# Will this change to a Trainium2 kernel pass its check?

The kernel runs 3 model parts in a row (swinl, vae, smol135) on the 8 cores of one Trainium2 chip. It is written with Tile and Bass and kept as a source tree under src/, which a build step joins into one file. The check builds it, runs it in the instruction-level simulator with the race detector on, and compares the outputs with a reference. The source before the change passes.

## The change

~~~diff
--- a/src/common/arena.py
+++ b/src/common/arena.py
@@ -33,10 +33,10 @@
 UP = [(f"s_wup{c}", B, 6, 768) for c in range(4)]
 UP_NEXT = [
     ("v_hn", B, 8, 512), ("v_p", B, 768), ("v_mx", F, 4), ("v_rec", F, 112), ("v_pt", B, 8, 112), ("v_ph", B, 4, 112), ("v_mix", B, 4, 112), ("v_yt", B, 4, 112), ("v_yo", B, 512),
-    ("d_wd", B, 2, 576), ("d_raw", B, 896), ("d_swap", B, 896), ("d_vnew", B, 3, 2, 64), ("d_sc", F, 12, 36), ("d_e", B, 12, 36), ("d_qa", F, 3, 18), ("d_qr", B, 2, 9, 2), ("d_kr", B, 3, 2),
-    ("d_nx", F, 18), ("d_mx", F, 18), ("d_m18", F, 1), ("d_dg", F, 18), ("d_mb", F, 18), ("d_es", F, 18), ("d_rec", F, 18), ("d_rs2", F, 18, 2), ("d_un", F, 18, 2), ("d_mix", B, 2, 9),
-    ("d_x", F, 5, 2), ("d_sq", B, 80), ("d_r", F, 32), ("d_t", F, 80), ("d_h", B, 80), ("d_x1", F, 5, 2), ("d_x1all", F, 8, 10),
-    ("d_hid", B, 32), ("d_gs", F, 32), ("d_part", F, 80), ("d_parts", F, 8, 80), ("d_tot", F, 80), ("d_y2", B, 80), ("d_yo", B, 640),
+    ("d_wd", B, 2, 576), ("d_raw", B, 256), ("d_swap", B, 256), ("d_rs", F, 1), ("d_h2", B, 5, 32), ("d_sq2", B, 5, 32), ("d_vnew", B, 3, 2, 64), ("d_sc", F, 12, 36), ("d_e", B, 12, 36), ("d_qa", F, 3, 18), ("d_qr", B, 2, 9, 2), ("d_kr", B, 3, 2),
+    ("d_nx", F, 18), ("d_mx", B, 18), ("d_m18", F, 1), ("d_dg", B, 18), ("d_mb", F, 18), ("d_es", F, 18), ("d_rec", F, 18), ("d_rs2", F, 18, 2), ("d_un", F, 18, 2), ("d_mix", B, 2, 9),
+    ("d_x", F, 5, 2), ("d_sq", B, 80), ("d_r", F, 32), ("d_h", B, 80), ("d_x1", F, 5, 2), ("d_x1all", F, 8, 10),
+    ("d_hid", B, 32), ("d_gs", F, 32), ("d_us", F, 32), ("d_part", F, 80), ("d_parts", F, 8, 80), ("d_tot", F, 80), ("d_y2", B, 80), ("d_yo", B, 640),
 ]
 DOWN = [(f"s_wdn{c}", B, 6, 768) for c in range(4)]
 STRETCHES = (((CONST,),), ((ATT,), (((CONVS,), (CONVS_NEXT,)), ATT_NEXT)), ((BACK_FIRST,), (BACK_NEXT,)), ((BACK,),), ((UP,), (UP_NEXT,)), ((DOWN,),))
--- a/src/common/exchange.py
+++ b/src/common/exchange.py
@@ -7,7 +7,7 @@
 def place(m):
     m.overs = 0
     m.sent, m.sent_by = m.tc.alloc_semaphore("sent"), [0] * 8
-    m.got = {n: m.tc.alloc_semaphore(f"got_{n}") for n in ("x", *(f"mix{g}{b}" for g in range(3) for b in range(2)), "st1", "tail", "st2", "st3", *(f"h{r}" for r in range(8)))}
+    m.got = {n: m.tc.alloc_semaphore(f"got_{n}") for n in ("x", *(f"mix{g}{b}" for g in range(3) for b in range(2)), "st1", "tail", "st2", "st3", *(f"h{r}" for r in range(8)), "x1", "parts")}
 def route(arm, rank, engines=16):
     there = logical_to_physical_core_id(arm.logical - arm.logical % 8 + rank)
     at = PhysicalAddress.from_phys(there)
@@ -52,11 +52,6 @@
 def over(m):
     m.overs += 1
     return m.st.pool(m.nc.gpsimd.memset(m.s.nil[:, m.overs : m.overs + 1], 0.0))
-def gather(m, every, mine, pattern):
-    out = every if not hasattr(every, "name") else every[:]
-    with m.tc.collective(replica_groups=EIGHT, shared_outs=[out], sems=1) as cc:
-        inc = cc.remote_dma_broadcast_einops(out, mine, remote_sem=cc.sems[0], repeat=pattern)
-        cc.wait_inc(cc.sems[0], inc, acquire=[out])
 def collect(m, there, parts):
     with m.tc.collective(replica_groups=EIGHT, shared_outs=[there[:]], sems=1, alternate_barrier_sems=True) as cc:
         for arm, r in arms(m):
@@ -66,10 +61,4 @@
             else:
                 cc.wait_entry_barrier(synchronizes=[there[:]])
                 cc.wait_inc(cc.sems[0], len(parts) * (3 * 16 + 4 * 8), acquire=[there[:]])
-def reduce_to_first(m, parts, mine):
-    with m.tc.collective(replica_groups=EIGHT, shared_outs=[parts[:]], sems=1, alternate_barrier_sems=True) as cc:
-        for arm, r in arms(m):
-            cc.remote_dma(parts[:, r, :], mine[:], remote_sem=cc.sems[0], **route(arm, 0))
-            if r == 0:
-                cc.wait_inc(cc.sems[0], 4 * 16 + 4 * 8, acquire=[parts[:]])
 
--- a/src/common/softmax.py
+++ b/src/common/softmax.py
@@ -1,17 +1,17 @@
-from src.common.api import ALU, EXP, X
+from src.common.api import ALU, BF16, EXP, X
 def neg_max(V, out, scores):
     return V.tensor_reduce(out=out, in_=scores, axis=X, op=ALU.max, negate=True)
 def exp(S, out, scores, neg):
     return S.activation(out=out, in_=scores, func=EXP, bias=neg)
 def spread_max(m, mx, n, banks, col, diag, there):
-    st, V, P, eye = m.st, m.nc.vector, m.nc.tensor, m.c.eye32
+    st, V, P, eye = m.st, m.nc.vector, m.nc.tensor, m.c.eye
     st.wait("pe", there)
-    turned, out = m.bank[banks[0]][0:n, 0:128], m.bank[banks[1]][:, 0:n]
+    turned, out = m.bank[banks[0]][0:n, 0:64].bitcast(BF16), m.bank[banks[1]][:, 0:n]
     e = st.pe(P.transpose(out=turned, in_=mx, identity=eye))
     st.wait("dve", e)
     e = st.dve(V.tensor_reduce(out=col[:n, :], in_=turned, axis=X, op=ALU.max))
     st.wait("dve", e)
     e = st.dve(V.tensor_scalar(out=diag[:n, :], in0=eye[:n, 0:n], scalar1=col[:n, :], scalar2=None, op0=ALU.mult))
     st.wait("pe", e)
-    return out, st.pe(P.matmul(out, lhsT=m.c.ones32[:n, :], rhs=diag[:n, :], start=True, stop=True))
+    return out, st.pe(P.matmul(out, lhsT=m.c.ones[:n, :], rhs=diag[:n, :], start=True, stop=True))
 
--- a/src/common/stream.py
+++ b/src/common/stream.py
@@ -18,10 +18,11 @@
             for small_view, src in small[each * k : each * k + each]:
                 q.dma_start(out=small_view, in_=src).then_inc(sem, 16)
         return out
-    def finished(self):
+    def finished(self, owner):
         done = {}
         for i, view in enumerate(self.views):
-            done.setdefault(self.event(i), []).append(self.m.placed[view.tensor.name][:])
+            if view.tensor.name.split("/")[-1].startswith(owner):
+                done.setdefault(self.event(i), []).append(self.m.placed[view.tensor.name][:])
         return done
 def cut(view, src, pieces):
     n = view.shape[1] // pieces
--- a/src/schedule.py
+++ b/src/schedule.py
@@ -24,29 +24,31 @@
         m.y0, m.y1 = nc.dram_tensor("y0_all", [1280, 768], BF16), nc.dram_tensor("y1_all", [768, 512], BF16)
         with tc.manual_schedule(engines={mybir.EngineType.Pool, mybir.EngineType.SP}):
             layers(m)
-def section(m, n, name, stages):
-    m.st, done = order.Steps(m, m.lanes[n]), {}
+def section(m, n, name, stages, late=lambda m: ()):
+    m.st, done, m.mark = order.Steps(m, m.lanes[n]), {}, None
     m.used.clear()
     with m.tc.tile_critical(name=name, done=done):
         stages(m)
+        used, behind = list(m.used.values()), late(m)
         for lane in order.Lanes._fields:
-            if m.st.count[lane]:
-                done[m.st.last(lane)] = order.whole(m.used.values())
+            sem, last = m.st.last(lane)
+            mark = m.mark[lane] if m.mark else last
+            if mark < last:
+                done[sem, mark], done[sem, last] = order.whole(used), order.whole(behind)
+            elif last:
+                done[sem, last] = order.whole(used)
         if n == 0:
-            for event, views in m.stream.finished().items():
+            for event, views in m.stream.finished("d_").items():
                 done.setdefault(event, []).extend(views)
 def layers(m):
     s, v, d = m.s, m.v, m.d
-    section(m, 0, "layers", through_vae)
+    section(m, 0, "layers", through_vae, lambda m: [m.s.yob, m.v.yo, m.bank[0], m.bank[5]])
     exchange.collect(m, m.y0, [(lambda r: m.y0[96 * cores.BLOCKS[r] : 96 * cores.BLOCKS[r] + 96, :], s.yo[:96, :]), (lambda r: m.y0[768 + 64 * r : 832 + 64 * r, :], s.yob[:64, :])])
     store(m, 0, m.y0, [(slice(0, 96), s.yo[:96, :]), (slice(768, 832), s.yob[:64, :])], [slice(96, 768), slice(832, 1280)])
+    exchange.collect(m, m.y1, [(lambda r: m.y1[96 * cores.BLOCKS[r] : 96 * cores.BLOCKS[r] + 96, :], v.yo[:96, :])])
     section(m, 1, "decode_attn", decode_attn.run)
-    exchange.gather(m, d.x1all, d.x1[:].rearrange("p f b -> p (f b)"), "R p f -> S p R f")
-    exchange.collect(m, m.y1, [(lambda r: m.y1[96 * cores.BLOCKS[r] : 96 * cores.BLOCKS[r] + 96, :], v.yo[:96, :])])
     store(m, 1, m.y1, [(slice(0, 96), v.yo[:96, :])], [slice(96, 768)])
-    section(m, 2, "decode_mlp", decode_mlp.share)
-    exchange.reduce_to_first(m, d.parts, d.part)
-    section(m, 3, "decode_total", decode_mlp.total)
+    section(m, 2, "decode_mlp", decode_mlp.run)
     m.nc.sync.dma_start(out=m.outs[2][:, :], in_=d.yo[:16, 0:576])
 def through_vae(m):
     swinl_back.run(m, swinl_front.run(m))
--- a/src/smol135/attn.py
+++ b/src/smol135/attn.py
@@ -1,30 +1,17 @@
-from src.smol135 import keys, mix, project, rms, rope, scores
+from src.common import exchange
+from src.smol135 import keys, mix, project, rope, scores
 def run(m):
-    d, turned, saved = m.d, {}, []
-    def turn(j, banks, *there):
-        turned[j] = keys.turn(m, j, banks, *there)
-    def save(j, *on):
-        saved.append((j, keys.save(m, turned[j], on)))
-        return saved[-1][1]
-    turn(0, (2, 3))
-    turn(1, (6, 7))
-    low = save(0, "act")
-    e = project.tokens(m)
-    as4 = lambda t: t.rearrange("p (r f b) -> p r f b", r=1, b=2)
-    e = rms.run(m, 0, d.x[:].unsqueeze(1), "smol135_g_a", as4(d.h[:, 0:10]), e, fill=lambda: low.extend(save(0, "dve")))
-    m.nc.scalar.preload_act_table_set("exp_and_others")
-    turn(2, (4, 5))
-    high = save(1, "dve", "act")
-    raw, swap, vnew = project.project(m, 1, e)
-    both = save(2, "dve", "act")
-    turn(3, (2, 3), *low)
-    turn(4, (6, 7), *high)
-    e = rope.run(m, (4, 5), raw, swap, *both)
-    low, high = save(3, "dve", "act"), save(4, "dve", "act")
-    turn(5, (2, 3), *low)
-    last = save(5, "dve", "act")
-    e = scores.scores(m, 0, 1, e, turned={3: low, 4: high, 5: last})
+    d, st = m.d, m.st
+    last = keys.flip(m, range(6, keys.UNITS), (2, 3, 6), ("act", "dve", "act"))
+    h, squares = project.tokens(m)
+    raw, swap, vnew = project.project(m, (1, 0), h, squares)
+    e = rope.run(m, (4, 7), raw, swap)
+    e = scores.scores(m, 0, 1, e, *last)
     halves = scores.softmax(m, 0, (5, 4), e)
     e = mix.mix(m, 3, 4, halves, vnew)
-    return mix.out(m, 5, e)
+    x1 = mix.out(m, 5, e)
+    st.wait("pool", x1)
+    for send in exchange.sends(m):
+        send.to_all(d.x1all[:, send.r, :], d.x1[:].rearrange("p f b -> p (f b)"), m.got["x1"])
+        send.finish()
 
--- a/src/smol135/keys.py
+++ b/src/smol135/keys.py
@@ -1,16 +1,16 @@
 from src.common import pipes
 from src.common.api import COPY
-def turn(m, j, banks, *there):
-    m.st.wait("pe", *there)
-    return [(m.d.kt[:, j, a:b, :].rearrange("p t k -> p (t k)"), *pipes.flips(m, bank, [m.d.kn[:, j, t, :] for t in range(a, b)])) for a, b, bank in ((0, 8, banks[0]), (8, 11, banks[1]))]
-def save(m, turned, on=("dve", "act")):
-    st, events = m.st, []
-    for (out, ps, there), engine in zip(turned, ("dve", "act")):
-        if engine in on:
-            st.wait(engine, there)
-            if engine == "dve":
-                events.append(st.dve(m.nc.vector.tensor_copy(out, ps)))
-            else:
-                events.append(st.act(m.nc.scalar.activation(out=out, in_=ps, func=COPY)))
-    return events
+from src.smol135.config import BLOCKS, PAIRS
+UNITS = -(-PAIRS * BLOCKS // 8)
+def flip(m, units, banks, on, *there):
+    d, st, out = m.d, m.st, []
+    flat = d.kn[:].rearrange("p j t k -> p (j t) k")
+    st.wait("pe", *m.loads["kn"], *there)
+    for unit, bank, engine in zip(units, banks, on):
+        a, b = 8 * unit, min(8 * unit + 8, PAIRS * BLOCKS)
+        ps, e = pipes.flips(m, bank, [flat[:, t, :] for t in range(a, b)])
+        keys = flat[:, a:b, :].rearrange("p t k -> p (t k)")
+        st.wait(engine, e)
+        out.append(st.dve(m.nc.vector.tensor_copy(keys, ps)) if engine == "dve" else st.act(m.nc.scalar.activation(out=keys, in_=ps, func=COPY)))
+    return out
 
--- a/src/smol135/mlp.py
+++ b/src/smol135/mlp.py
@@ -1,27 +1,43 @@
-from src.common import pipes
-from src.common.api import ALU, BF16, SILU
-from src.smol135 import rms
+from src.common import exchange, pipes
+from src.common.api import ALU, BF16, SILU, SQRT
+from src.common.consts import column
 from src.smol135.config import FEATS
 N = 16
 def by_core(t):
     return t.rearrange("p (r f b) -> p r f b", r=8, b=2)
 def share(m):
     d, st, V, S, P = m.d, m.st, m.nc.vector, m.nc.scalar, m.nc.tensor
-    h = by_core(d.h[:])
-    pipes.warm(m, 1, 12)
-    e = rms.run(m, 0, d.x1all[:].rearrange("p r (f b) -> p r f b", b=2), "smol135_g_m", h)
+    x, h, sq = d.x1all[:].rearrange("p r (f b) -> p r f b", b=2), by_core(d.h[:]), by_core(d.sq[:])
+    S.preload_act_table_set("sqrt_and_others")
+    pipes.warm(m, 3, 10)
+    st.wait("dve", (m.got["x1"], 16))
+    squares = st.dve(V.tensor_tensor(out=sq, in0=x, in1=x, op=ALU.mult))
+    gain = column(m, "smol135_g_m", n=FEATS).unsqueeze(1).unsqueeze(3).broadcast_to([128, 8, FEATS, 2])
+    weighted = st.dve(V.tensor_tensor(out=h, in0=x, in1=gain, op=ALU.mult))
+    st.wait("pe", squares)
+    for k in range(FEATS):
+        i = P.matmul(m.bank[0][:, 0:N], lhsT=m.c.ones[:], rhs=sq[:, :, k, :], start=k == 0, stop=k == FEATS - 1)
+    st.wait("act", st.pe(i))
+    e = st.act(S.activation(out=d.r[:, 0:N], in_=m.bank[0][:, 0:N], func=SQRT, scale=1.0 / 576, bias=m.c.eps[:, 1:2]))
     S.preload_act_table_set("silu_and_others")
-    st.wait("pe", e)
+    st.wait("pe", weighted)
     done = []
     for n, w in enumerate((d.wg, d.wu)):
         for j in range(2):
             for k in range(FEATS):
                 i = P.matmul(m.bank[1 + n][:96, N * j : N * j + N], lhsT=w[:, k, 96 * j : 96 * j + 96], rhs=h[:, :, k, :], start=k == 0, stop=k == FEATS - 1)
         done.append(st.pe(i))
-    st.wait("act", done[0])
-    e = st.act(S.activation(out=d.gs[:96, :], in_=m.bank[1][:96, 0 : 2 * N], func=SILU))
-    st.wait("dve", done[1], e)
-    e = st.dve(V.tensor_tensor(out=d.hid[:96, :], in0=m.bank[2][:96, 0 : 2 * N], in1=d.gs[:96, :], op=ALU.mult))
+    st.wait("dve", e)
+    st.wait("dve", st.dve(V.reciprocal(d.r[:, N : 2 * N], d.r[:, 0:N])), done[0])
+    two = lambda t: t.rearrange("p (j n) -> p j n", j=2)
+    inverse = d.r[:96, N : 2 * N].unsqueeze(1).broadcast_to([96, 2, N])
+    e = st.dve(V.tensor_tensor(out=two(d.gs[:96, :]), in0=two(m.bank[1][:96, 0 : 2 * N]), in1=inverse, op=ALU.mult))
+    st.wait("act", e)
+    gate = st.act(S.activation(out=d.gs[:96, :], in_=d.gs[:96, :], func=SILU))
+    st.wait("dve", done[1])
+    e = st.dve(V.tensor_tensor(out=two(d.us[:96, :]), in0=two(m.bank[2][:96, 0 : 2 * N]), in1=inverse, op=ALU.mult))
+    st.wait("dve", gate, e)
+    e = st.dve(V.tensor_tensor(out=d.hid[:96, :], in0=d.us[:96, :], in1=d.gs[:96, :], op=ALU.mult))
     st.wait("pe", e)
     for f in range(FEATS):
         n = 128 if f < 4 else 64
@@ -30,8 +46,15 @@
     st.wait("dve", st.pe(i))
     V.tensor_copy(d.part[:, 0:64], m.bank[3][:, 0:64])
     return st.dve(V.tensor_copy(d.part[:64, 64:80], m.bank[3][:64, 64:80]))
-def total(m):
+def run(m):
     d, st, V, P = m.d, m.st, m.nc.vector, m.nc.tensor
+    st.wait("pool", share(m))
+    for send in exchange.sends(m):
+        send.to(0, d.parts[:, send.r, :], d.part[:], m.got["parts"], 8)
+        if send.r == 0:
+            m.nc.gpsimd.wait_ge(m.got["parts"], 64)
+        send.finish()
+    st.wait("dve", exchange.over(m))
     for half in (4, 2, 1):
         out = d.parts[:, 0:half, :] if half > 1 else d.tot[:].unsqueeze(1)
         st.wait("dve", st.dve(V.tensor_tensor(out=out, in0=d.parts[:, 0:half, :], in1=d.parts[:, half : 2 * half, :], op=ALU.add)))
@@ -41,5 +64,5 @@
     for f in range(FEATS):
         i = P.transpose(out=ps[:, 128 * f : 128 * f + 128], in_=d.y2[:, N * f : N * f + N], identity=m.c.eye)
     st.wait("dve", st.pe(i))
-    return st.dve(V.tensor_copy(d.yo[:N, :], ps))
+    st.dve(V.tensor_copy(d.yo[:N, :], ps))
 
--- a/src/smol135/prep.py
+++ b/src/smol135/prep.py
@@ -1,7 +1,7 @@
 def run(m):
     d, st, G = m.d, m.st, m.nc.gpsimd
     st.wait("pool", m.up3, m.conv2)
-    fills = [(d.sc[:, 11, :], -1e30)] + [(t[:], 0.0) for t in (d.vnew, d.kr, d.qr, d.raw, d.swap, d.x, d.x1, d.part, d.parts)]
+    fills = [(d.sc[:, 11, :], -1e30)] + [(t[:], 0.0) for t in (d.vnew, d.kr, d.qr, d.h2, d.sq2, d.x, d.x1, d.part, d.parts)]
     fills += [(t[64:128, 4, :], 0.0) for t in (d.w3, d.wg, d.wu)]
     for view, value in fills:
         if view.shape[0] < 128:
--- a/src/smol135/project.py
+++ b/src/smol135/project.py
@@ -1,26 +1,40 @@
-from src.common.api import COPY, ds
-from src.smol135.config import FEATS, GROUPS
+from src.common.api import ALU, COPY, ds
+from src.common.consts import column
+from src.smol135.config import EPS, FEATS, GROUPS
 from src.vae.config import N
 def tokens(m, *there):
     d, st, V = m.d, m.st, m.nc.vector
     st.wait("dve", *there)
     e = st.dve(V.tensor_copy(d.x[:, 0:4, :], m.v.yt[:, :, ds(m.pid_dve * 2 + N, 2)]))
     st.wait("dve", e)
-    return st.dve(V.tensor_copy(d.x[0:64, 4, :], d.x[0:64, 0, :]))
-def project(m, bank, *there):
-    d, st, V, S, P = m.d, m.st, m.nc.vector, m.nc.scalar, m.nc.tensor
-    rows = lambda g, n: m.bank[bank][32 * g : 32 * g + 2, 0:n]
-    st.wait("pe", *there)
+    e = st.dve(V.tensor_copy(d.x[0:64, 4, :], d.x[0:64, 0, :]))
+    st.wait("dve", e)
+    gain = column(m, "smol135_g_a", n=FEATS).unsqueeze(2).broadcast_to([128, FEATS, 2])
+    h = st.dve(V.tensor_tensor(out=d.h2[:, :, 0:2], in0=d.x[:], in1=gain, op=ALU.mult))
+    return h, st.dve(V.tensor_tensor(out=d.sq2[:, :, 0:2], in0=d.x[:], in1=d.x[:], op=ALU.mult))
+def project(m, banks, h, squares):
+    d, st, V, S, P, G = m.d, m.st, m.nc.vector, m.nc.scalar, m.nc.tensor, m.nc.gpsimd
+    rows = lambda bank, g, n: m.bank[bank][32 * g : 32 * g + 32, 0:n]
+    st.wait("pe", h)
     for k in range(FEATS):
         for g, (a, b) in enumerate(GROUPS):
-            i = P.matmul(rows(g, b - a), lhsT=d.h[:, 2 * k : 2 * k + 2], rhs=d.w3[:, k, a:b], start=k == 0, stop=k == FEATS - 1)
-    st.wait("act", st.pe(i))
-    for g, (a, b) in enumerate(GROUPS[:3]):
-        raw = st.act(S.activation(out=d.raw[:2, 64 + a : 64 + b], in_=rows(g, b - a), func=COPY))
-        st.wait("dve", raw)
-        halves = lambda t: t[:2, 64 + a : 64 + b].rearrange("p (h c i) -> p h c i", c=2, i=32)
-        for c in range(2):
-            swap = V.tensor_copy(halves(d.swap)[:, :, c, :], halves(d.raw)[:, :, 1 - c, :])
-    swap = st.dve(swap)
-    return raw, swap, st.dve(V.tensor_copy(d.vnew[:2, :, 0, :], rows(3, 192).rearrange("p (h i) -> p h i", i=64)))
+            i = P.matmul(rows(banks[0], g, b - a), lhsT=d.h2[:, k, :], rhs=d.w3[:, k, a:b], start=k == 0, stop=k == FEATS - 1)
+    done = st.pe(i)
+    st.wait("pe", squares)
+    for k in range(FEATS):
+        for g in range(4):
+            i = P.matmul(rows(banks[1], g, 1), lhsT=d.sq2[:, k, :], rhs=m.c.ones[:, 0:1], start=k == 0, stop=k == FEATS - 1)
+    st.wait("dve", st.pe(i))
+    e = st.dve(V.tensor_scalar(out=d.rs[:], in0=m.bank[banks[1]][:, 0:1], scalar1=1.0 / 576, scalar2=EPS, op0=ALU.mult, op1=ALU.add))
+    st.wait("pool", e)
+    e = st.pool(G.tensor_tensor(out=d.rs[:], in0=d.rs[:], in1=m.c.eps[:, 2:3], op=ALU.pow))
+    st.wait("act", done, e)
+    raw = st.act(S.activation(out=d.raw[:, 0:192], in_=m.bank[banks[0]][:, 0:192], func=COPY, scale=d.rs[:]))
+    raw = st.act(S.activation(out=d.raw[0:96, 192:256], in_=m.bank[banks[0]][0:96, 192:256], func=COPY, scale=d.rs[0:96]))
+    st.wait("dve", raw)
+    halves = lambda t: t[0:96, :].rearrange("p (h c i) -> p h c i", c=2, i=32)
+    for c in range(2):
+        i = V.tensor_copy(halves(d.swap)[:, :, c, :], halves(d.raw)[:, :, 1 - c, :])
+    swap = st.dve(i)
+    return raw, swap, st.dve(V.tensor_copy(d.vnew[:2, :, 0, :], d.raw[96:98, 0:192].rearrange("p (h i) -> p h i", i=64)))
 
--- a/src/smol135/rms.py
+++ /dev/null
@@ -1,25 +0,0 @@
-from src.common.api import ALU, SQRT
-from src.common.consts import column
-from src.smol135.config import FEATS
-def run(m, bank, x, gain, out, *there, fill=None):
-    d, st, V, P, S = m.d, m.st, m.nc.vector, m.nc.tensor, m.nc.scalar
-    r, b = x.shape[1], x.shape[3]
-    n = r * b
-    sq, t = (v[:, 0 : 5 * n].rearrange("p (r f b) -> p r f b", r=r, b=b) for v in (d.sq, d.t))
-    st.wait("dve", *there)
-    e = st.dve(V.tensor_tensor(out=sq, in0=x, in1=x, op=ALU.mult))
-    st.wait("pe", e)
-    for k in range(FEATS):
-        i = P.matmul(m.bank[bank][:, 0:n], lhsT=m.c.ones[:], rhs=sq[:, :, k, :], start=k == 0, stop=k == FEATS - 1)
-    st.wait("act", st.pe(i))
-    g = column(m, gain, n=FEATS).unsqueeze(1).unsqueeze(3).broadcast_to([128, r, FEATS, b])
-    weighted = st.dve(V.tensor_tensor(out=t, in0=x, in1=g, op=ALU.mult))
-    e = st.act(S.activation(out=d.r[:, 0:n], in_=m.bank[bank][:, 0:n], func=SQRT, scale=1.0 / 576, bias=m.c.eps[:, 1:2]))
-    if fill:
-        fill()
-    st.wait("dve", e)
-    e = st.dve(V.reciprocal(d.r[:, n : 2 * n], d.r[:, 0:n]))
-    st.wait("dve", e, weighted)
-    s = d.r[:, n : 2 * n].rearrange("p (r b) -> p r b", b=b).unsqueeze(2).broadcast_to([128, r, FEATS, b])
-    return st.dve(V.tensor_tensor(out=out, in0=t, in1=s, op=ALU.mult))
-
--- a/src/smol135/rope.py
+++ b/src/smol135/rope.py
@@ -1,14 +1,18 @@
 from src.common.api import ALU, COPY
 from src.smol135.config import HEADS
-def run(m, banks, raw, swap, *free):
-    d, st, V, S, P = m.d, m.st, m.nc.vector, m.nc.scalar, m.nc.tensor
-    turned = []
-    st.wait("pe", *free)
+def turn(m, bank, src):
+    for n in range(13):
+        g, i = divmod(n, 4)
+        parts = [(0, 128, g, i - 1)] if i else [(64, 64, g, 0)] * (n < 12) + [(0, 64, g - 1, 3)] * (n > 0)
+        for at, wide, g, head in parts:
+            rows = slice(32 * g, 32 * g + 2)
+            last = m.nc.tensor.matmul(m.bank[bank][at : at + wide, 2 * n : 2 * n + 2], lhsT=src[rows, 64 * head : 64 * head + wide], rhs=m.c.eye[rows, rows], start=True, stop=True)
+    return m.st.pe(last)
+def run(m, banks, raw, swap):
+    d, st, V, S, turned = m.d, m.st, m.nc.vector, m.nc.scalar, []
     for src, bank, there in ((d.raw, banks[0], raw), (d.swap, banks[1], swap)):
         st.wait("pe", there)
-        for n in range(13):
-            i = P.matmul(m.bank[bank][:, 2 * n : 2 * n + 2], lhsT=src[0:2, 64 * n : 64 * n + 128], rhs=m.c.eye[0:2, 0:2], start=True, stop=True)
-        turned.append(st.pe(i))
+        turned.append(turn(m, bank, src))
     keys = d.kr[0:64, :, :].rearrange("p h b -> p b h")
     jobs = ((0, 1, HEADS, d.qr[0:64, :, :, 0], 1), (1, 0, HEADS, d.qr[64:128, :, :, 1], 1), (0, 10, 3, keys, 0))
     st.wait("act", turned[0])
--- a/src/smol135/scores.py
+++ b/src/smol135/scores.py
@@ -1,7 +1,7 @@
 from src.common import softmax as rows
 from src.common.api import ALU, EXP, X, XY
 from src.smol135.config import BLOCKS, COLS, PAIRS
-def scores(m, cached, new, *there, turned):
+def scores(m, cached, new, *there):
     d, st, V, P = m.d, m.st, m.nc.vector, m.nc.tensor
     q = lambda j: d.qr[:, j // 3, 3 * (j % 3) : 3 * (j % 3) + 3, :].rearrange("p g c -> p (g c)")
     st.wait("pe", *there)
@@ -9,7 +9,6 @@
         i = P.matmul(m.bank[new][0:2, COLS * j : COLS * j + COLS], lhsT=d.kr[:, j % 3, :], rhs=q(j), start=True, stop=True)
     e = st.pe(i)
     for j in range(PAIRS):
-        st.wait("pe", *turned.get(j, ()))
         for t in range(BLOCKS):
             at = 36 * t + COLS * j
             i = P.matmul(m.bank[cached][:, at : at + COLS], lhsT=d.kt[:, j, t, :], rhs=q(j), start=True, stop=True)
@@ -37,6 +36,5 @@
     for h, there in enumerate((low, high)):
         st.wait("act", there)
         out.append(st.act(S.activation(out=d.e[:, 6 * h : 6 * h + 6, :], in_=d.sc[:, 6 * h : 6 * h + 6, :], func=EXP)))
-    S.preload_act_table_set("sqrt_and_others")
     return out
 
--- a/src/vae/attend.py
+++ b/src/vae/attend.py
@@ -79,6 +79,7 @@
     for o, e in enumerate(pipes.dense(m, spots, v.wo, v.mix)):
         st.wait("dve", e)
         yt = st.dve(V.scalar_tensor_tensor(out=v.yt[:, o, :], in0=spots[o], scalar=column(m, "vae_b_o", o), in1=v.xin[:, o, :], op0=ALU.add, op1=ALU.add))
+    m.mark = dict(m.st.count)
     m.yob = layer1.rows(m, mlp.LATER[0], m.s.yob, [m.s.yb[:, f, :] for f in range(6)], yb, on="act")
     return yt
 
--- a/src/vae/first.py
+++ b/src/vae/first.py
@@ -1,4 +1,5 @@
 from src.common import exchange, norms, pipes
+from src.smol135 import keys
 from src.smol135 import plan as decode_plan
 from src.swinl import mlp
 from src.vae import fold, gn, plan
@@ -9,7 +10,7 @@
     m.biases = m.stream.send(plan.biases(m))
     st.wait("sp", m.sent1)
     m.loads["q"] = m.stream.send(plan.attention(m, "q"), depth=4)
-    m.stream.send(decode_plan.cache(m, "k", range(6)), depth=4)
+    m.loads["kn"] = m.stream.send(decode_plan.cache(m, "k", range(6)), depth=4)
     V.memset(v.s1[:, :, XS : XS + 1], 0.0)
     V.memset(v.s2[:, :, XS - 1 : XS], 0.0)
     spots = pipes.pairs(m, FIRST, XS - 1)
@@ -32,6 +33,6 @@
         send.finish()
     m.sent2 = exchange.over(m)
     m.folded = fold.run(m, (2, 3))
-    pipes.warm(m, 7, 6)
+    m.flipped = keys.flip(m, (0,), (7,), ("act",))
     return spots
 
--- a/src/vae/normed.py
+++ b/src/vae/normed.py
@@ -5,7 +5,7 @@
 def run(m):
     v, st, V, S = m.v, m.st, m.nc.vector, m.nc.scalar
     def fill():
-        m.up3 = mlp.later_up(m, 16, 24)
+        m.up3 = mlp.later_up(m, 16, 24, *m.flipped)
         pipes.warm(m, 0, 8)
     scale = norms.group_scale(m, NORM, v.st3, (m.got["st3"], 16), "vae_g_at", "vae_b_at", fill)
     st.wait("dve", scale, m.xin)
--- a/src/vae/queries.py
+++ b/src/vae/queries.py
@@ -1,6 +1,7 @@
 from src.common import pipes
 from src.common.api import ALU
 from src.common.consts import column
+from src.smol135 import keys
 from src.smol135 import plan as decode_plan
 from src.swinl import mlp
 from src.vae import plan
@@ -28,5 +29,6 @@
         st.wait("dve", e)
         out, ps = (v.q2[:, o, :], spots[o]) if o < TILES else (v.row[0:1, :], row)
         q2 = st.dve(V.tensor_scalar(out=out, in0=ps, scalar1=SCALE, scalar2=None, op0=ALU.mult))
+    keys.flip(m, (4, 5), (2, 3), ("dve", "dve"), q2)
     return q2, hidden
 
--- a/src/vae/second.py
+++ b/src/vae/second.py
@@ -1,5 +1,6 @@
 from src.common import exchange, norms, pipes
 from src.common.api import IDENT
+from src.smol135 import keys
 from src.swinl import mlp, out
 from src.swinl import plan as layer1
 from src.vae import gn, plan
@@ -37,4 +38,5 @@
     m.conv2 = done[-1]
     m.x2r = out.save_rest(m, 0, mlp.rest(m, 0))
     m.yo = out.rows(m, 1, m.s.yo, out.tiles(m), m.x2, m.x2r)
+    m.flipped += keys.flip(m, (1, 2, 3), (7, 0, 1), ("act", "dve", "dve"), *m.flipped, m.x2r, m.yo)
 
~~~

## Review

The diff adds m.mark in src/vae/attend.py after the yt loop and moves flips of d.kn into stages of the first section, layers. This look opens src/vae/attend.py from the diff hunk upward: which banks, engines and waits does the attention use before m.mark is taken, and which of them meet the banks and tiles of keys.flip?

~~~text
$ cat -n src/vae/attend.py | sed -n '1,80p'
1	from src.common import pipes, softmax
2	from src.common.api import ALU, BF16, COPY, IDENT
3	from src.common.consts import column
4	from src.swinl import mlp
5	from src.swinl import out as layer1
6	from src.swinl.config import HIDDEN
7	from src.vae.config import ALL, N, TILES
8	SCORES, ROWS, TURNED, SUMS, HERE, VALUES, OUT = (1, 2), (0, 3, 4, 6), (7, 1), 2, (0, 3, 4, 6), (7, 1, 2, 0), (3, 4, 6, 7)
9	def rows_of_h(m, n):
10	    v = m.v
11	    ps, e = pipes.flips(m, ROWS[n], [v.ht[:, r, k, :] for r in (2 * n, 2 * n + 1) for k in range(4)])
12	    return e, v.hn[:N, 2 * n : 2 * n + 2, :].rearrange("p r c -> p (r c)"), ps
13	def run(m, q2, hidden):
14	    v, st, V, S, P = m.v, m.st, m.nc.vector, m.nc.scalar, m.nc.tensor
15	    mlp.later_down(m, hidden, 0, HIDDEN // 2)
16	    S.preload_act_table_set("exp_and_others")
17	    st.wait("pe", q2)
18	    scores, turned, best = [m.bank[b][:ALL, 0:384] for b in SCORES], [], []
19	    for c, ps in enumerate(scores):
20	        P.matmul(ps, lhsT=v.row[0:1, :], rhs=v.one[0:1, :], start=True, stop=False, skip_group_check=True)
21	        for r in range(4 * c, 4 * c + 4):
22	            st.wait("pe", (m.got[f"h{r}"], 2))
23	            for k in range(TILES):
24	                i = P.matmul(ps[:, 96 * (r % 4) : 96 * (r % 4) + 96], lhsT=v.q2[:, k, :], rhs=v.ht[:, r, k, :], start=False, stop=k == TILES - 1, skip_group_check=True)
25	        e = st.pe(i)
26	        st.wait("pe", hidden[15])
27	        turned += [rows_of_h(m, n) for n in (2 * c, 2 * c + 1)]
28	        st.wait("dve", e)
29	        best.append(softmax.neg_max(V, v.mx[:ALL, c : c + 1], ps))
30	    st.wait("dve", st.dve(best[1]))
31	    top = st.dve(V.tensor_tensor(out=v.mx[:ALL, 2:3], in0=v.mx[:ALL, 0:1], in1=v.mx[:ALL, 1:2], op=ALU.min))
32	    rows = []
33	    for n in (0, 1, 2, 3):
34	        e, out, ps = turned[n]
35	        if n < 2:
36	            st.wait("dve", e)
37	            rows.append(st.dve(V.tensor_copy(out, ps)))
38	    later = mlp.later_down(m, hidden, HIDDEN // 2, HIDDEN)
39	    st.wait("act", top)
40	    for c in range(2):
41	        e = st.act(softmax.exp(S, v.p[:ALL, 384 * c : 384 * c + 384], scores[c], v.mx[:ALL, 2:3]))
42	        st.wait("pe", e)
43	        ps = m.bank[TURNED[c]][:N, 0 : 2 * ALL].bitcast(BF16)
44	        for t in range(4):
45	            i = P.transpose(out=ps[:, ALL * t : ALL * t + ALL], in_=v.p[:ALL, N * (4 * c + t) : N * (4 * c + t) + N], identity=m.c.eye[:ALL, :ALL])
46	        st.wait("dve", st.pe(i))
47	        pt = st.dve(V.tensor_copy(v.pt[:N, 4 * c : 4 * c + 4, :].rearrange("p t q -> p (t q)"), ps))
48	        rows.append(pt)
49	    for n in (2, 3):
50	        e, out, ps = turned[n]
51	        st.wait("act", e)
52	        rows.append(st.act(S.activation(out=out, in_=ps, func=COPY)))
53	    st.wait("act", later)
54	    yb = st.act(S.activation(out=m.s.yb[:].rearrange("p f t -> p (f t)"), in_=m.bank[mlp.LATER[0]][:, 0:384], func=COPY))
55	    st.wait("pe", *rows)
56	    sums = m.bank[SUMS][:, 0:ALL]
57	    for t in range(8):
58	        i = P.matmul(sums, lhsT=m.c.ones[:N, :], rhs=v.pt[:N, t, :], start=t == 0, stop=t == 7)
59	    st.wait("dve", st.pe(i))
60	    rec = st.dve(V.reciprocal(v.rec[:], sums))
61	    here = [m.bank[b][:, 0:ALL] for b in HERE]
62	    for c in range(TILES):
63	        for t in range(8):
64	            i = P.matmul(here[c], lhsT=v.hn[:N, t, 128 * c : 128 * c + 128], rhs=v.pt[:N, t, :], start=t == 0, stop=t == 7)
65	        st.wait("dve", st.pe(i), rec)
66	        ph = st.dve(V.tensor_tensor(out=v.ph[:, c, :], in0=here[c], in1=v.rec[:], op=ALU.mult))
67	    st.wait("pe", ph, *m.loads["v"])
68	    spots = [m.bank[b][:, 0:ALL] for b in VALUES]
69	    mix = [None, None]
70	    for o, e in enumerate(pipes.dense(m, spots, v.wv, v.ph)):
71	        b = column(m, "vae_b_v", o)
72	        st.wait(("dve", "act")[o % 2], e)
73	        if o % 2 == 0:
74	            mix[0] = st.dve(V.tensor_scalar(out=v.mix[:, o, :], in0=spots[o], scalar1=b, scalar2=None, op0=ALU.add))
75	        else:
76	            mix[1] = st.act(S.activation(out=v.mix[:, o, :], in_=spots[o], func=IDENT, bias=b))
77	    st.wait("pe", *mix, *m.loads["o"])
78	    spots = [m.bank[b][:, 0:ALL] for b in OUT]
79	    for o, e in enumerate(pipes.dense(m, spots, v.wo, v.mix)):
80	        st.wait("dve", e)
~~~

Attention scores use banks 1 and 2 and the row flips banks 0 and 3 first (lines 8, 18 to 27), behind waits on q2 and hidden[15], while the diff flips key units 4 and 5 into banks 2 and 3 and drops the events. This look opens src/vae/queries.py from its hunk: where are q2 and hidden made, and on which banks and engines?

~~~text
$ cat -n src/vae/queries.py | sed -n '1,40p'
1	from src.common import pipes
2	from src.common.api import ALU
3	from src.common.consts import column
4	from src.smol135 import plan as decode_plan
5	from src.swinl import mlp
6	from src.vae import plan
7	from src.vae.config import ALL, NORM, SCALE, TILES
8	def run(m, h):
9	    v, st, V, P = m.v, m.st, m.nc.vector, m.nc.tensor
10	    st.wait("sp", m.conv2, *((m.got[f"h{r}"], 2) for r in range(8)))
11	    m.loads["o"] = m.stream.send(plan.attention(m, "o"))
12	    m.stream.send(decode_plan.projections(m) + decode_plan.cache(m, "v", range(6)) + decode_plan.out(m) + decode_plan.mlp(m))
13	    V.memset(v.one[0:1, :], 1.0)
14	    bias = st.dve(V.tensor_copy(v.bk[:], column(m, "vae_b_k", n=4)))
15	    hidden = mlp.later_gelu(m, (m.up1, m.up2, m.up3))
16	    spots = [m.bank[o][:, 0:ALL] for o in range(TILES)]
17	    st.wait("pe", *h, m.xin, m.yo, *m.loads["q"])
18	    for o, e in enumerate(pipes.dense(m, spots, v.wq, v.h, v.h8)):
19	        st.wait("dve", e)
20	        q = st.dve(V.tensor_scalar(out=v.qt[:, o, :], in0=spots[o], scalar1=column(m, "vae_b_q", o), scalar2=None, op0=ALU.add))
21	    st.wait("pe", q, bias)
22	    there = pipes.dense(m, spots, v.wkt, v.qt)
23	    row = m.bank[NORM][0:1, 0:ALL]
24	    for e in range(TILES):
25	        i = P.matmul(row, lhsT=v.bk[:, e : e + 1], rhs=v.qt[:, e, :], start=e == 0, stop=e == TILES - 1)
26	    there.append(st.pe(i))
27	    for o, e in enumerate(there):
28	        st.wait("dve", e)
29	        out, ps = (v.q2[:, o, :], spots[o]) if o < TILES else (v.row[0:1, :], row)
30	        q2 = st.dve(V.tensor_scalar(out=out, in0=ps, scalar1=SCALE, scalar2=None, op0=ALU.mult))
31	    return q2, hidden
~~~

From the import line of src/vae/attend.py, hidden[15], later_down and LATER come from src/swinl/mlp.py. This look reads that file: which engine and instruction does hidden[15] name?

~~~text
$ cat -n src/swinl/mlp.py | sed -n '1,80p'
1	from src.common.api import ALU, GELU
2	from src.common.consts import column
3	from src.swinl import ln2, oproj, plan
4	from src.swinl.config import HIDDEN
5	RING = (4, 5, 0, 1)
6	LATER = (5, 6, 7)
7	def split(m, batch, x1, *there):
8	    s, st, V, out = m.s, m.st, m.nc.vector, []
9	    for (ps, cols), e in zip(oproj.spots(m, batch), there):
10	        n = ps.shape[0]
11	        st.wait("dve", e)
12	        st.wait("dve", st.dve(V.tensor_copy(x1[:n, 0, cols], ps)))
13	        out.append(st.dve(V.tensor_tensor(out=x1[:n, 1, cols], in0=ps, in1=x1[:n, 0, cols], op=ALU.subtract)))
14	    return out
15	def up(m, u, ps, src, start=True):
16	    for k in range(6):
17	        i = m.nc.tensor.matmul(ps, lhsT=m.s.wup[u // 6][:, k, 128 * (u % 6) : 128 * (u % 6) + 128], rhs=src[:, k, :], start=start and k == 0, stop=k == 5, skip_group_check=True)
18	    return i
19	def down(m, u, spots, hid, first):
20	    for k, out in enumerate(spots):
21	        f = first + k
22	        i = m.nc.tensor.matmul(out, lhsT=m.s.wdn[u // 6][:, u % 6, 128 * f : 128 * f + 128], rhs=hid[:, u, :], start=u == 0 and k == 0, stop=u == HIDDEN - 1, skip_group_check=True)
23	    return i
24	def residual(m, spots, x1, first):
25	    P, n = m.nc.tensor, spots[0].shape[1]
26	    plan.landed(m, "pe", plan.BD)
27	    for k, out in enumerate(spots):
28	        cols = slice(128 * (first + k), 128 * (first + k) + 128)
29	        for part in range(2):
30	            P.matmul(out, lhsT=x1[:n, part, cols], rhs=m.c.eye[:n, :n], start=False, stop=False, skip_group_check=True)
31	        P.matmul(out, lhsT=m.s.bd[0:1, cols], rhs=m.c.ones[0:1, 0:n], start=False, stop=False, skip_group_check=True)
32	def gelu(m, u, ps, hid):
33	    return m.st.act(m.nc.scalar.activation(out=hid[:, u, :], in_=ps, func=GELU, bias=column(m, "swinl_b_up", u)))
34	def run(m, h2t, high, later):
35	    s, st = m.s, m.st
36	    tiles = [m.bank[6][:, 100 * k : 100 * k + 100] for k in range(4)]
37	    x1 = split(m, 0, s.x1, high, high)
38	    h2b = ln2.later(m, later)
39	    x1b = split(m, 1, s.x1b, h2b, h2b)
40	    done = []
41	    for u in range(HIDDEN):
42	        st.wait("pe", *(h2t if u == 0 else x1[u - 2 : u - 1] if u in (2, 3) else done[u - 4 : u - 3] if u >= 4 else ()), *m.loads["up", u // 6])
43	        ps = m.bank[RING[u % 4]][:, 0:100]
44	        st.wait("act", st.pe(up(m, u, ps, s.h2t)))
45	        done.append(gelu(m, u, ps, s.hid))
46	        if u == 18:
47	            m.h2tb = ln2.turn(m, h2b, x1b[1])
48	        if u >= 2:
49	            st.wait("pe", done[u - 2], *m.loads["down", (u - 2) // 6])
50	            down(m, u - 2, tiles, s.hid, 0)
51	            if u == 8:
52	                st.wait("pe", *x1)
53	                residual(m, tiles, s.x1, 0)
54	    for u in (HIDDEN - 2, HIDDEN - 1):
55	        st.wait("pe", done[u])
56	        i = down(m, u, tiles, s.hid, 0)
57	    return st.pe(i)
58	def rest(m, bank):
59	    s, tiles = m.s, [m.bank[bank][:, 100 * k : 100 * k + 100] for k in range(2)]
60	    m.st.wait("pe", *m.loads["rest"])
61	    for u in range(HIDDEN):
62	        i = down(m, u, tiles, s.hid, 4)
63	        if u == 1:
64	            residual(m, tiles, s.x1, 4)
65	    return m.st.pe(i)
66	def later_up(m, a, b, *there):
67	    s, st = m.s, m.st
68	    st.wait("pe", m.h2tb, *there)
69	    for u in range(a, b):
70	        i = up(m, u, m.bank[LATER[u // 8]][:, 64 * (u % 8) : 64 * (u % 8) + 64], s.h2tb, start=u % 8 == 0)
71	    return st.pe(i)
72	def later_gelu(m, banks):
73	    m.nc.scalar.preload_act_table_set("gelu_apprx_tanh_and_others")
74	    out = []
75	    for u in range(HIDDEN):
76	        m.st.wait("act", banks[u // 8])
77	        out.append(gelu(m, u, m.bank[LATER[u // 8]][:, 64 * (u % 8) : 64 * (u % 8) + 64], m.s.hidb))
78	    return out
79	def later_down(m, hidden, a, b):
80	    s, st = m.s, m.st
~~~

In src/swinl/mlp.py line 33 makes hidden[15] an Activation event; src/vae/queries.py line 30 makes q2 a Vector event issued before the new flips. Open hazard: PE rewriting banks 2 and 3 against the Vector copies of key units 4 and 5. This look reads lines 79 onward: does later_down make PE wait for a Vector event?

~~~text
$ cat -n src/swinl/mlp.py | sed -n '79,110p'
79	def later_down(m, hidden, a, b):
80	    s, st = m.s, m.st
81	    spots = [m.bank[LATER[0]][:, 64 * f : 64 * f + 64] for f in range(6)]
82	    for u in range(a, b):
83	        st.wait("pe", hidden[max(u, 7)])
84	        i = down(m, u, spots, s.hidb, 0)
85	        if u == 0:
86	            residual(m, spots, s.x1b, 0)
87	    return st.pe(i)
~~~

The flips in the diff and src/vae/attend.py line 11 both go through pipes.flips, named in src/common/pipes.py by the import. This look reads that file: does flips, dense or warm carry a wait on the earlier reader of its bank, and what do they write?

~~~text
$ cat -n src/common/pipes.py | sed -n '1,60p'
1	from src.common.api import BF16
2	def dense(m, spots, w, *sources):
3	    st, out = m.st, []
4	    for o in range(4):
5	        at = 0
6	        for src in sources:
7	            n = src.shape[2]
8	            for k in range(4):
9	                i = m.nc.tensor.matmul(spots[o][:, at : at + n], lhsT=w[:, k, 128 * o : 128 * o + 128], rhs=src[:, k, :], start=k == 0, stop=k == 3)
10	            at += n
11	        out.append(st.pe(i))
12	    return out
13	def pairs(m, banks, n):
14	    return [m.bank[banks[o // 2]][:, 256 * (o % 2) : 256 * (o % 2) + n] for o in range(4)]
15	def conv(m, spots, w, src, there):
16	    st, P, n, out = m.st, m.nc.tensor, spots[0].shape[1], []
17	    for k in range(4):
18	        st.wait("pe", *there[k])
19	        for o in range(4):
20	            for j in range(3):
21	                i = P.matmul(spots[o], lhsT=w[:, k, j, 128 * o : 128 * o + 128], rhs=src[:, k, j : j + n], start=False, stop=k == 3 and j == 2, skip_group_check=True)
22	            if k == 3 and o % 2:
23	                out.append(st.pe(i))
24	    return out
25	def flips(m, bank, blocks):
26	    ps = m.bank[bank][: blocks[0].shape[1]].bitcast(BF16)
27	    for n, block in enumerate(blocks):
28	        i = m.nc.tensor.transpose(out=ps[:, 128 * n : 128 * n + 128], in_=block, identity=m.c.eye)
29	    return ps[:, 0 : 128 * len(blocks)], m.st.pe(i)
30	def warm(m, bank, n, start=True):
31	    for _ in range(n):
32	        m.nc.tensor.matmul(m.bank[bank][:, 256:512], lhsT=m.c.eye, rhs=m.c.tab16[:], start=start, stop=True, skip_group_check=True)
~~~

The section function in the diff builds order.Steps and walks order.Lanes._fields. This look searches src for where they are defined and for every other use of the events.

~~~text
$ grep -rnE 'class Steps|class Lanes|def (wait|last|whole|dve|pe|act|pool)|wait_ge|then_inc|self\.count|\.seen|m\.used' src
src/swinl/front.py:50:    nc.vector.tensor_copy(c.tab16[:, 128:256], c.tab32[:, 128:256]).then_inc(l.dve, 1)
src/swinl/attn.py:11:        P.wait_ge(l.pool, at.pool + p + 1)
src/swinl/attn.py:12:        P.wait_ge(l.act, at.act + ACT[f"k{g}"])
src/swinl/attn.py:16:        P.wait_ge(l.act, at.act + ACT[f"X{u - 4}"])
src/swinl/attn.py:23:    i.then_inc(l.pe, 1)
src/swinl/attn.py:26:    V.wait_ge(l.pe, at.pe + PE[f"S{u}"])
src/swinl/attn.py:27:    softmax.neg_max(V, s.mx[:, u : u + 1], unit(m, u)).then_inc(l.dve, 1)
src/swinl/attn.py:31:        S.wait_ge(l.pe, at.pe + max(PE[f"T{p - 3}"], PE[f"U{p - 3}"]))
src/swinl/attn.py:32:    S.wait_ge(l.dve, at.dve + DVE[f"M{u}"])
src/swinl/attn.py:33:    softmax.exp(S, s.p[:, u % 15, 0:320], unit(m, u), s.mx[:, u : u + 1]).then_inc(l.act, 1)
src/swinl/attn.py:36:    P.wait_ge(l.act, at.act + ACT[f"X{UNITS * p + 4}"])
src/swinl/attn.py:39:        P.wait_ge(*((l.act, at.act + ACT[before]) if before in ACT else (l.dve, at.dve + DVE[before])))
src/swinl/attn.py:47:    i.then_inc(l.pe, 1)
src/swinl/attn.py:52:        q.wait_ge(l.pe, at.pe + PE[f"O{(p - 4) // 2}"])
src/swinl/attn.py:53:    q.wait_ge(l.pe, at.pe + PE[f"{'TU'[j]}{p}"])
src/swinl/attn.py:57:        q.activation(out=out, in_=ps, func=COPY).then_inc(l.act, 1)
src/swinl/attn.py:59:        q.tensor_copy(out, ps).then_inc(l.dve, 1)
src/swinl/attn.py:63:        P.wait_ge(*((l.act, at.act + ACT[name]) if name in ACT else (l.dve, at.dve + DVE[name])))
src/swinl/attn.py:72:    last.then_inc(l.pe, 1)
src/swinl/attn.py:74:    m.nc.scalar.wait_ge(l.pe, at.pe + PE[f"O{g}"])
src/swinl/attn.py:75:    m.nc.scalar.activation(out=m.s.ln[:], in_=m.bank[7][:, 0:320], func=LN).then_inc(l.act, 1)
src/swinl/attn.py:78:    S.wait_ge(l.act, at.act + ACT[f"L{g}"])
src/swinl/attn.py:80:        S.wait_ge(l.dve, at.dve + DVE["N0"])
src/swinl/attn.py:81:    S.activation(out=s.rec[:, g % 2, :], in_=s.ln[:], func=EXP, scale=-1.0).then_inc(l.act, 1)
src/swinl/attn.py:84:    V.wait_ge(l.act, at.act + ACT[f"R{g}"])
src/swinl/attn.py:85:    V.tensor_tensor(out=s.mix[g][:], in0=m.bank[6][:, 0:320], in1=s.rec[:, g % 2, :], op=ALU.mult).then_inc(l.dve, 1)
src/swinl/qkv.py:9:        P.wait_ge(*((l.act, at.act + ACT[before]) if before in ACT else (l.dve, at.dve + DVE[before])))
src/swinl/qkv.py:15:            P.wait_ge(l.act if f % 2 else l.dve, (at.act if f % 2 else at.dve) - 2 + f // 2)
src/swinl/qkv.py:22:    i.then_inc(l.pe, 1)
src/swinl/qkv.py:29:    q.wait_ge(l.pe, at.pe + PE[name.upper()])
src/swinl/qkv.py:31:        q.activation(out=s.kt[:, n, :], in_=bank[:, 0:320], func=IDENT, bias=column(m, "swinl_b_k", n)).then_inc(l.act, 1)
src/swinl/qkv.py:33:        q.tensor_scalar(out=s.qt[:, n, :], in0=bank[:, 0:320], scalar1=column(m, "swinl_b_q", n), scalar2=SCALE, op0=ALU.add, op1=ALU.mult).then_inc(l.dve, 1)
src/swinl/qkv.py:36:        q.tensor_tensor(out=s.v[:p, n, :], in0=bank[:p, 0:384], in1=s.bv[:p, :], op=ALU.add).then_inc(l.dve, 1)
src/swinl/qkv.py:40:        G.wait_ge(l.pool, at.pool)
src/swinl/qkv.py:42:        G.wait_ge(l.dve, at.dve + DVE[f"q{g}"])
src/swinl/qkv.py:45:    i.then_inc(l.pool, 1)
src/swinl/ln1.py:12:        i.then_inc(l.dve, 1)
src/swinl/ln1.py:13:        V.wait_ge(l.dve, dve + BN[t])
src/swinl/ln1.py:14:        V.bn_aggr(out=s.mv[:p, t, :], in_=s.st[:p, t, :, :].rearrange("p c s -> p (c s)")).then_inc(l.dve, 1)
src/swinl/ln1.py:15:        S.wait_ge(l.dve, dve + BN[t] + 1)
(93 lines in all)
~~~

The files read before showed later_down waiting on the Activation events hidden[max(u, 7)], and flips issuing transposes without a wait; the list cut off before the Steps lines. This look follows the diff's m.used and m.st names narrowed to the order and stage code: where is Steps, and what stands between queries.run and attend.run?

~~~text
$ grep -rnE 'class Steps|class Lanes|def wait|def last|def whole|attend\.|queries\.|d_kn|d_kt|\bkn\b|\bkt\b.*d\.|m\.used|auto_wait|race' src
src/schedule.py:29:    m.used.clear()
src/schedule.py:34:                done[m.st.last(lane)] = order.whole(m.used.values())
src/schedule.py:56:    q2, hidden = queries.run(m, h)
src/schedule.py:57:    yt = attend.run(m, q2, hidden)
src/common/arena.py:19:    ("d_kn", B, 6, 11, 128), ("d_vn", B, 6, 11, 128), ("v_ht", B, 8, 4, 96), ("v_xin", F, 4, 112),
src/common/arena.py:70:    m.used, m.placed = {}, {}
src/common/arena.py:72:        setattr(m, owner, Owner(m.used))
src/common/arena.py:92:    m.bank = Banks([nc.alloc_psum_tensor(f"bank{b}", [128, 512], F32) for b in range(8)], m.used)
src/common/arena.py:93:    m.d.name("kt", m.d.kn, m.d.kn)
src/common/order.py:5:def whole(tensors):
src/common/order.py:7:class Steps:
src/common/order.py:29:    def wait(self, name, *events):
src/common/order.py:40:    def last(self, name):
src/smol135/plan.py:2:    t, src = (m.d.kn if n == "k" else m.d.vn), m.ins[f"smol135_{n}_past"]
src/smol135/keys.py:5:    return [(m.d.kt[:, j, a:b, :].rearrange("p t k -> p (t k)"), *pipes.flips(m, bank, [m.d.kn[:, j, t, :] for t in range(a, b)])) for a, b, bank in ((0, 8, banks[0]), (8, 11, banks[1]))]
~~~

The grep showed that m.d.kt is a second name of kn (src/common/arena.py:93) and that Steps lies in src/common/order.py, with queries.run directly before attend.run in src/schedule.py. This look reads src/common/order.py: does wait cover the named count alone, and is each engine's count a plain running number?

~~~text
$ cat -n src/common/order.py | sed -n '1,60p'
1	from collections import namedtuple
2	Lanes = namedtuple("Lanes", "pe act dve pool")
3	def lanes(m, name):
4	    return Lanes(*(m.tc.alloc_semaphore(f"{name}_{e}") for e in Lanes._fields))
5	def whole(tensors):
6	    return [t[:] for t in tensors]
7	class Steps:
8	    def __init__(self, m, l):
9	        nc = m.nc
10	        self.lanes = l
11	        self.engines = dict(pe=nc.tensor, act=nc.scalar, dve=nc.vector, pool=nc.gpsimd, sp=nc.sync)
12	        self.count = dict.fromkeys(Lanes._fields, 0)
13	        self.known = {e: {} for e in self.engines}
14	        self.told = {}
15	    def step(self, name, instruction):
16	        sem = getattr(self.lanes, name)
17	        instruction.then_inc(sem, 1)
18	        self.count[name] += 1
19	        self.told[id(sem), self.count[name]] = dict(self.known[name])
20	        return sem, self.count[name]
21	    def pe(self, instruction):
22	        return self.step("pe", instruction)
23	    def act(self, instruction):
24	        return self.step("act", instruction)
25	    def dve(self, instruction):
26	        return self.step("dve", instruction)
27	    def pool(self, instruction):
28	        return self.step("pool", instruction)
29	    def wait(self, name, *events):
30	        known = self.known[name]
31	        for sem, n in events:
32	            if known.get(id(sem), 0) < n:
33	                self.engines[name].wait_ge(sem, n)
34	                known[id(sem)] = n
35	                for k, v in self.told.get((id(sem), n), {}).items():
36	                    known[k] = max(known.get(k, 0), v)
37	    def skip(self, **counts):
38	        for name, n in counts.items():
39	            self.count[name] += n
40	    def last(self, name):
41	        return getattr(self.lanes, name), self.count[name]
~~~

This look goes to src/schedule.py lines 18 to 72 for section, which the diff rewrites, and for its stages: in what order do first, second, queries and attend issue, and does anything between the query flips and the scores make PE wait for the Vector engine?

~~~text
$ cat -n src/schedule.py | sed -n '18,72p'
18	        arena.draw(m, stack)
19	        m.lanes = [order.lanes(m, n) for n in "abcd"]
20	        m.stream = stream.Stream(m)
21	        exchange.place(m)
22	        consts.place(m)
23	        nc = m.nc
24	        m.y0, m.y1 = nc.dram_tensor("y0_all", [1280, 768], BF16), nc.dram_tensor("y1_all", [768, 512], BF16)
25	        with tc.manual_schedule(engines={mybir.EngineType.Pool, mybir.EngineType.SP}):
26	            layers(m)
27	def section(m, n, name, stages):
28	    m.st, done = order.Steps(m, m.lanes[n]), {}
29	    m.used.clear()
30	    with m.tc.tile_critical(name=name, done=done):
31	        stages(m)
32	        for lane in order.Lanes._fields:
33	            if m.st.count[lane]:
34	                done[m.st.last(lane)] = order.whole(m.used.values())
35	        if n == 0:
36	            for event, views in m.stream.finished().items():
37	                done.setdefault(event, []).extend(views)
38	def layers(m):
39	    s, v, d = m.s, m.v, m.d
40	    section(m, 0, "layers", through_vae)
41	    exchange.collect(m, m.y0, [(lambda r: m.y0[96 * cores.BLOCKS[r] : 96 * cores.BLOCKS[r] + 96, :], s.yo[:96, :]), (lambda r: m.y0[768 + 64 * r : 832 + 64 * r, :], s.yob[:64, :])])
42	    store(m, 0, m.y0, [(slice(0, 96), s.yo[:96, :]), (slice(768, 832), s.yob[:64, :])], [slice(96, 768), slice(832, 1280)])
43	    section(m, 1, "decode_attn", decode_attn.run)
44	    exchange.gather(m, d.x1all, d.x1[:].rearrange("p f b -> p (f b)"), "R p f -> S p R f")
45	    exchange.collect(m, m.y1, [(lambda r: m.y1[96 * cores.BLOCKS[r] : 96 * cores.BLOCKS[r] + 96, :], v.yo[:96, :])])
46	    store(m, 1, m.y1, [(slice(0, 96), v.yo[:96, :])], [slice(96, 768)])
47	    section(m, 2, "decode_mlp", decode_mlp.share)
48	    exchange.reduce_to_first(m, d.parts, d.part)
49	    section(m, 3, "decode_total", decode_mlp.total)
50	    m.nc.sync.dma_start(out=m.outs[2][:, :], in_=d.yo[:16, 0:576])
51	def through_vae(m):
52	    swinl_back.run(m, swinl_front.run(m))
53	    second.run(m, first.run(m))
54	    h = normed.run(m)
55	    decode_prep.run(m)
56	    q2, hidden = queries.run(m, h)
57	    yt = attend.run(m, q2, hidden)
58	    vae_rows.run(m, 0, yt)
59	def store(m, n, there, own, others):
60	    for arm in m.tc.SwitchCoreId([mybir.EngineType.SP], n=exchange.ARMS):
61	        if arm.logical % 8 == 0:
62	            for rows, mine in own:
63	                m.nc.sync.dma_start(out=m.outs[n][rows, :], in_=mine)
64	            for rows in others:
65	                m.nc.sync.dma_start(out=m.outs[n][rows, :], in_=there[rows, :])
~~~

An open hazard is a read of bank 3 by the Vector copy of unit 5 against the PE rewrite from src/vae/attend.py:27. This look searches docs for the race detector named by the check: does it judge accesses by semaphore order or only by simulated time?

~~~text
$ grep -rnE '[Rr]ace.?[Dd]etect|happens.before|vector.clock|data race' docs
(library or docs, not printed)
~~~

Steps.wait in src/common/order.py:29-36 issues waits for the named counts and takes over what the signalling engine knew at them, through_vae puts attend directly after queries, and docs/trainium-docs/memories/02-psum.md states that the detector judges two engines' unordered accesses by bank and quadrant. The remaining cover could be the h semaphores of src/vae/attend.py:22: where are they incremented, before or after the query flips?

~~~text
$ grep -rnE 'got\[|\.ht\b|NORM\b.*=|^def sends|h8' src/vae
src/vae/first.py:19:    scale = norms.group_scale(m, NORM, v.st1, (m.got["st1"], 16), "vae_g_r1", "vae_b_r1")
src/vae/first.py:22:    there = gn.activate(m, v.s1, lambda k: v.xs[:, :, k], WIDE, 2, scale, (m.got["tail"], 2), m.x2)
src/vae/first.py:31:        send.to_all(v.st2[:, send.r, :], v.sum2[:], m.got["st2"])
src/vae/queries.py:10:    st.wait("sp", m.conv2, *((m.got[f"h{r}"], 2) for r in range(8)))
src/vae/queries.py:18:    for o, e in enumerate(pipes.dense(m, spots, v.wq, v.h, v.h8)):
src/vae/config.py:5:FIRST, SECOND, NORM = (0, 1), (2, 3), 4
src/vae/normed.py:10:    scale = norms.group_scale(m, NORM, v.st3, (m.got["st3"], 16), "vae_g_at", "vae_b_at", fill)
src/vae/normed.py:14:    for h, a, b in ((v.h, 0, N), (v.h8, N, ALL)):
src/vae/normed.py:24:        send.to_all(v.ht[:, send.r, :, :].rearrange("p k t -> p (k t)"), v.h[:].rearrange("p k t -> p (k t)"), m.got[f"h{send.r}"])
src/vae/attend.py:11:    ps, e = pipes.flips(m, ROWS[n], [v.ht[:, r, k, :] for r in (2 * n, 2 * n + 1) for k in range(4)])
src/vae/attend.py:22:            st.wait("pe", (m.got[f"h{r}"], 2))
src/vae/attend.py:24:                i = P.matmul(ps[:, 96 * (r % 4) : 96 * (r % 4) + 96], lhsT=v.q2[:, k, :], rhs=v.ht[:, r, k, :], start=False, stop=k == TILES - 1, skip_group_check=True)
src/vae/second.py:12:    scale = norms.group_scale(m, NORM, v.st2, (m.got["st2"], 16), "vae_g_r2", "vae_b_r2")
src/vae/second.py:34:        send.to_all(v.st3[:, send.r, :], v.sum3[:], m.got["st3"])
~~~

The docs grep pointed to docs/trainium-docs/memories/02-psum.md lines 189 and 206 on two engines in one PSUM bank. This look reads around them: does an access pair by TensorE and VectorE with no semaphore path raise an error in the detector even where the simulated times do not overlap?

~~~text
$ cat -n docs/trainium-docs/memories/02-psum.md | sed -n '180,215p'
(library or docs, not printed)
~~~

The h signals are sent from src/vae/normed.py:24, a stage that src/schedule.py issues before queries, so they show no dependence on the flips. The PSUM page says that unordered accesses of two engines to one bank and quadrant are reported. Does the check confirm that the missing wait on key units 4 and 5 fails the kernel?

## Verdict

1. The change adds keys.flip(m, (4, 5), (2, 3), ("dve", "dve"), q2) at the end of src/vae/queries.py and drops the two returned copy events. TensorE fills banks 2 and 3; VectorE copies them into kn.
2. Before, the last VectorE reads of these banks were the q2 reads (queries.py:27-30). The wait on q2 at src/vae/attend.py:17 covered them.
3. Now the copies come after q2 in the VectorE order, and q2 is still what is returned. Steps.wait (src/common/order.py:29-36) waits for exactly the count named, so attend.py:17 does not reach the copies.
4. TensorE also waits for hidden events (src/vae/attend.py:26, src/swinl/mlp.py:83), which are Activation events (mlp.py:33), and for h semaphores whose sends stand in src/vae/normed.py:24, a stage issued before queries. None of them follows the copies. src/schedule.py:56-57 puts nothing in between.
5. rows_of_h(1) writes bank 3 at attend.py:27, and the second scores write bank 2 at attend.py:20 and 24. Neither pipes.flips (src/common/pipes.py:25-29) nor those lines wait for VectorE. The rewrites are unordered against the copies, and docs/trainium-docs/memories/02-psum.md:206 says that such a pair is reported. This risk weighs most and likely fires.
6. Left open: the done marks of section, the x1 and parts exchange, the bank order of units 1 to 3, the new arena sizes and the deferred rms. No line read makes them fail.

Forecast: data race.

## The check

~~~text
tile_stack_swinl_vae_smol135.py: 43 modules, 1655 lines
E   concourse.bass_interp.WorkerRaceCondition: Worker process crashed during simulation: 3 (exit code 1), 5 (exit code 1), 7 (exit code 1)
E   Worker 3 raised bass_rust.PsumBankConflict: PSUM bank conflict (core 2): PE WRITE(bank3) and the earlier DVE READ(bank3) both use PSUM bank 3, partitions 0-31, and nothing orders them: the earlier instruction is DVE instruction #186 and engine PE is only synchronized with DVE instructions through #184. Two engines may not access one 2048-byte PSUM bank within the same 32-partition quadrant at the same time, reads included and whether or not their bytes overlap (here partitions 0-127 on DVE and 0-95 on PE): the bank is one single-ported RAM per partition and the hardware does not arbitrate. On trn2 the NEFF runs to completion and NRT reports TRAINIUM_NC_ERROR_TYPE_PSUM_COLLISION (NRT_EXEC_COMPLETED_WITH_ERR, code 1004), a colliding read can return corrupted data and a colliding Activation or DVE write is mostly dropped; measured for every pairing of a PE write, an Activation read or write and a DVE read or write in one block, clean across quadrants and across banks. Order the two with a semaphore wait, or put them on different banks. (neuron-cc's scheduler fences such pairs, in a 
E   Prior Instruction I-6983 : DVE TensorCopy wait:S[a_pe]>=123 out=[dt.bfloat16@timed_kernel/d_kn_144_set+5120:[[8448, 128], [1, 1024]]] in=[dt.bfloat16@bank3_set:[[1024, 128], [1, 1024]]]  update:S[a_dve]++1 layer=timed_kernel
E   Current Instruction I-7110 :  PE Matmult out=[dt.bfloat16@bank3_set:[[1024, 96], [1, 128]]] in=[dt.bfloat16@timed_kernel/c_tab16_95_set:[[256, 128], [1, 128]], dt.bfloat16@timed_kernel/v_ht_146_set+768:[[3072, 128], [1, 96]]] start_tensor_calc=True stop_tensor_calc=True is_transpose=True tile_size=(128, 128) tile_position=(0, 0)  layer=timed_kernel
E   Prior READ AP: PhysicalAccessPattern(ap=[[1024, 128], [1, 1024]], offset=0, dtype=dt.bfloat16, dynamic_ap_info=None, memref='bank3', memsetref='bank3_set', shape_register=None, bass_ap=None)
E   Current WRITE AP: PhysicalAccessPattern(ap=[[1024, 96], [1, 128]], offset=0, dtype=dt.bfloat16, dynamic_ap_info=None, memref='bank3', memsetref='bank3_set', shape_register=None, bass_ap=None)
E   Prior Instruction Traceback:
E     File "test_sim_stack_swinl_vae_smol135.py", line 1161, in test_tile_stack_swinl_vae_smol135
E       _rtest()
E     File "test_sim_stack_swinl_vae_smol135.py", line 867, in test_tile_stack_swinl_vae_smol135
E       _ret = tile_stack_swinl_vae_smol135_kernel(tc, ins, outs)
E     File "src/main.py:21, in tile_stack_swinl_vae_smol135_kernel
E       schedule__run(tc, ins, outs)
E     File "src/schedule.py:26, in schedule__run
E       schedule__layers(m)
E     File "src/schedule.py:45, in schedule__layers
E       schedule__section(m, 0, "layers", schedule__through_vae, lambda m: [m.s.yob, m.v.yo, m.bank[0], m.bank[5]])
E     File "src/schedule.py:31, in schedule__section
E       stages(m)
E     File "src/schedule.py:58, in schedule__through_vae
E       q2, hidden = vae_queries__run(m, h)
E     File "src/vae/queries.py:32, in vae_queries__run
E       smol135_keys__flip(m, (4, 5), (2, 3), ("dve", "dve"), q2)
E     File "src/smol135/keys.py:14, in smol135_keys__flip
E       out.append(st.dve(m.nc.vector.tensor_copy(keys, ps)) if engine == "dve" else st.act(m.nc.scalar.activation(out=keys, in_=ps, func=common_api__COPY)))
E   Current Instruction Traceback:
E     File "test_sim_stack_swinl_vae_smol135.py", line 1161, in test_tile_stack_swinl_vae_smol135
E       _rtest()
E     File "test_sim_stack_swinl_vae_smol135.py", line 867, in test_tile_stack_swinl_vae_smol135
E       _ret = tile_stack_swinl_vae_smol135_kernel(tc, ins, outs)
E     File "src/main.py:21, in tile_stack_swinl_vae_smol135_kernel
E       schedule__run(tc, ins, outs)
E     File "src/schedule.py:26, in schedule__run
E       schedule__layers(m)
E     File "src/schedule.py:45, in schedule__layers
E       schedule__section(m, 0, "layers", schedule__through_vae, lambda m: [m.s.yob, m.v.yo, m.bank[0], m.bank[5]])
E     File "src/schedule.py:31, in schedule__section
E       stages(m)
E     File "src/schedule.py:59, in schedule__through_vae
E       yt = vae_attend__run(m, q2, hidden)
...
E       ps, e = common_pipes__flips(m, vae_attend__ROWS[n], [v.ht[:, r, k, :] for r in (2 * n, 2 * n + 1) for k in range(4)])
E     File "src/common/pipes.py:28, in common_pipes__flips
E       i = m.nc.tensor.transpose(out=ps[:, 128 * n : 128 * n + 128], in_=block, identity=m.c.eye)
E   (The other workers' errors are in this exception's `raised`, and on stderr.)
1 failed
~~~

## Finding the cause

The check reported the hazard named before: PE writes bank 3 in rows_of_h while the Vector copy of key unit 5 reads it, and PE knows the Vector lane through instruction 184 against 186. Does the kernel pass once the dropped events are kept and PE waits for them before the first row flips?

Worker 3 raised PsumBankConflict on core 2: a PE transpose from rows_of_h (src/vae/attend.py:11) writes bank 3 while nothing orders it after the DVE TensorCopy from bank 3 into d_kn, issued by keys.flip in src/vae/queries.py:32. PE is synchronized with DVE instructions through #184 and the copy is #186. The change added this flip of key units 4 and 5 through banks 2 and 3 after q2 and discarded the copy events. The wait on q2 at src/vae/attend.py:17 covers an earlier DVE count, and hidden[15] is an Activation event. PE therefore reuses bank 3 for the second row flip, and bank 2 for the second half of the scores, without a wait for the copies.

~~~diff
--- a/src/vae/attend.py
+++ b/src/vae/attend.py
@@ -23,7 +23,7 @@
             for k in range(TILES):
                 i = P.matmul(ps[:, 96 * (r % 4) : 96 * (r % 4) + 96], lhsT=v.q2[:, k, :], rhs=v.ht[:, r, k, :], start=False, stop=k == TILES - 1, skip_group_check=True)
         e = st.pe(i)
-        st.wait("pe", hidden[15])
+        st.wait("pe", hidden[15], *m.flipped)
         turned += [rows_of_h(m, n) for n in (2 * c, 2 * c + 1)]
         st.wait("dve", e)
         best.append(softmax.neg_max(V, v.mx[:ALL, c : c + 1], ps))
--- a/src/vae/queries.py
+++ b/src/vae/queries.py
@@ -29,6 +29,6 @@
         st.wait("dve", e)
         out, ps = (v.q2[:, o, :], spots[o]) if o < TILES else (v.row[0:1, :], row)
         q2 = st.dve(V.tensor_scalar(out=out, in0=ps, scalar1=SCALE, scalar2=None, op0=ALU.mult))
-    keys.flip(m, (4, 5), (2, 3), ("dve", "dve"), q2)
+    m.flipped = keys.flip(m, (4, 5), (2, 3), ("dve", "dve"), q2)
     return q2, hidden
 
~~~

PE now waits for both Vector copies after the first half of the scores in bank 1 and before the first write of banks 3 and 2. The copies depend on PE flips that stand earlier in the PE order, so no cycle arises. The kernel likely passes; a different fault behind this one stays possible.

~~~text
tile_stack_swinl_vae_smol135.py: 43 modules, 1655 lines
E   concourse.bass_interp.WorkerRaceCondition: Worker process crashed during simulation: 1 (exit code 1), 2 (exit code 1), 3 (exit code 1), 4 (exit code 1), 5 (exit code 1), 6 (exit code 1), 7 (exit code 1), 8 (exit code 1)
E   Worker 1 raised bass_rust.PsumBankConflict: PSUM bank conflict (core 0): PE WRITE(bank4) and the earlier PE WRITE(bank4) both use PSUM bank 4, partitions 64-95, and nothing orders them: the earlier instruction is PE instruction #1509 and engine PE is only synchronized with PE instructions through #1508. PSUM collision: two Tensor Engine matmuls from different row tiles (stationary operands at SBUF partitions 0 and 32, tiling mode 32x64) write the same PSUM bank quadrant (partitions 64-127 and 64-127) without ordering. The PE array runs different row tiles of one tiling mode concurrently; on trn2 this is NRT error 1004 (PSUM_COLLISION) at 4 or more fp32 columns per matmul and silently wrong sums at 1-2 columns. Order the two with a semaphore wait, or put them on different banks. (neuron-cc's scheduler fences such pairs, in a pass concourse does not run; Tile serializes the accesses to each PSUM bank.)
E   Prior Instruction I-7990 :  PE Matmult wait:S[b_act]>=4 out=[dt.float32@bank4_set+32768:[[512, 64], [1, 2]]] in=[dt.bfloat16@timed_kernel/c_tab16_95_set:[[256, 2], [1, 2]], dt.bfloat16@timed_kernel/d_raw_219_set:[[256, 2], [1, 64]]] start_tensor_calc=True stop_tensor_calc=True tile_size=(32, 64) tile_position=(0, 64)  layer=timed_kernel
E   Current Instruction I-7994 :  PE Matmult out=[dt.float32@bank4_set+32776:[[512, 64], [1, 2]]] in=[dt.bfloat16@timed_kernel/c_tab16_95_set+8224:[[256, 2], [1, 2]], dt.bfloat16@timed_kernel/d_raw_219_set+8192:[[256, 2], [1, 64]]] start_tensor_calc=True stop_tensor_calc=True tile_size=(32, 64) tile_position=(32, 64)  layer=timed_kernel
E   Prior WRITE AP: PhysicalAccessPattern(ap=[[512, 64], [1, 2]], offset=32768, dtype=dt.float32, dynamic_ap_info=None, memref='bank4', memsetref='bank4_set', shape_register=None, bass_ap=None)
E   Current WRITE AP: PhysicalAccessPattern(ap=[[512, 64], [1, 2]], offset=32776, dtype=dt.float32, dynamic_ap_info=None, memref='bank4', memsetref='bank4_set', shape_register=None, bass_ap=None)
E   Prior Instruction Traceback:
E     File "test_sim_stack_swinl_vae_smol135.py", line 1161, in test_tile_stack_swinl_vae_smol135
E       _rtest()
E     File "test_sim_stack_swinl_vae_smol135.py", line 867, in test_tile_stack_swinl_vae_smol135
E       _ret = tile_stack_swinl_vae_smol135_kernel(tc, ins, outs)
E     File "src/main.py:21, in tile_stack_swinl_vae_smol135_kernel
E       schedule__run(tc, ins, outs)
E     File "src/schedule.py:26, in schedule__run
E       schedule__layers(m)
E     File "src/schedule.py:49, in schedule__layers
E       schedule__section(m, 1, "decode_attn", smol135_attn__run)
E     File "src/schedule.py:31, in schedule__section
E       stages(m)
E     File "src/smol135/attn.py:8, in smol135_attn__run
E       e = smol135_rope__run(m, (4, 7), raw, swap)
E     File "src/smol135/rope.py:15, in smol135_rope__run
E       turned.append(smol135_rope__turn(m, bank, src))
E     File "src/smol135/rope.py:9, in smol135_rope__turn
E       last = m.nc.tensor.matmul(m.bank[bank][at : at + wide, 2 * n : 2 * n + 2], lhsT=src[rows, 64 * head : 64 * head + wide], rhs=m.c.eye[rows, rows], start=True, stop=True)
E   Current Instruction Traceback:
E     File "test_sim_stack_swinl_vae_smol135.py", line 1161, in test_tile_stack_swinl_vae_smol135
E       _rtest()
E     File "test_sim_stack_swinl_vae_smol135.py", line 867, in test_tile_stack_swinl_vae_smol135
E       _ret = tile_stack_swinl_vae_smol135_kernel(tc, ins, outs)
E     File "src/main.py:21, in tile_stack_swinl_vae_smol135_kernel
E       schedule__run(tc, ins, outs)
E     File "src/schedule.py:26, in schedule__run
E       schedule__layers(m)
E     File "src/schedule.py:49, in schedule__layers
E       schedule__section(m, 1, "decode_attn", smol135_attn__run)
E     File "src/schedule.py:31, in schedule__section
E       stages(m)
E     File "src/smol135/attn.py:8, in smol135_attn__run
E       e = smol135_rope__run(m, (4, 7), raw, swap)
...
E       turned.append(smol135_rope__turn(m, bank, src))
E     File "src/smol135/rope.py:9, in smol135_rope__turn
E       last = m.nc.tensor.matmul(m.bank[bank][at : at + wide, 2 * n : 2 * n + 2], lhsT=src[rows, 64 * head : 64 * head + wide], rhs=m.c.eye[rows, rows], start=True, stop=True)
E   (The other workers' errors are in this exception's `raised`, and on stderr.)
1 failed
~~~

The bank 3 fault is not printed any more; all eight workers crashed, and worker 1 stops on rope.turn, where two K=2 matmuls from row tiles 0 and 32 write bank 4, partitions 64 to 127. This look searches the docs for row and column tiles: which pairs of tiles on one bank may run unordered, and does a change of tiling mode order them?

~~~text
$ grep -rnE 'row tile|column tile|tiling mode' docs
(library or docs, not printed)
~~~

Whether a longer contraction over src rows 0 to 95 reads only written, finite values depends on the group widths and on c.eye. This look follows GROUPS from the project.py hunk: what are its widths, and how are eye and HEADS defined and used?

~~~text
$ grep -rnE 'GROUPS|HEADS|EPS\b|m\.c\.eye|c\.eye|eye =|\"eye|tab16|tab32' src
src/swinl/config.py:1:D, HEADS, HEAD = 768, 12, 32
src/swinl/config.py:5:SCALE, EPS = 0.176776695, 1e-5
src/swinl/ln2.py:26:            i = P.transpose(out=spot(f), in_=s.h2[:n, 384 * half + 128 * f : 384 * half + 128 * f + 128], identity=m.c.eye[:n, :n])
src/swinl/ln2.py:54:        i = m.nc.tensor.transpose(out=spot(f), in_=s.h2b[:n, 128 * f : 128 * f + 128], identity=m.c.eye[:n, :n])
src/swinl/mlp.py:30:            P.matmul(out, lhsT=x1[:n, part, cols], rhs=m.c.eye[:n, :n], start=False, stop=False, skip_group_check=True)
src/swinl/front.py:50:    nc.vector.tensor_copy(c.tab16[:, 128:256], c.tab32[:, 128:256]).then_inc(l.dve, 1)
src/swinl/attn.py:46:        i = P.transpose(out=ps[:, col : col + 128], in_=s.p[:, UNITS * (p % 3) + tile, 128 * k : 128 * k + 128], identity=m.c.eye)
src/swinl/plan.py:15:    out += [(c.tab32[:, 0:128], m.tables[:, 0:128])] + weight(s.wq, "w_q")
src/swinl/plan.py:16:    out += [(c.tab32[:, 128:256], m.tables[:, 128:256])] + weight(s.wk, "w_k") + bias(0) + weight(s.wv, "w_v")
src/swinl/plan.py:22:    return out + [(c.tab32[:, 256:428], m.tables[:, 256:428]), (c.edge[:], m.edges[ds(pid * 128, 128), :])]
src/swinl/out.py:22:        i = m.nc.tensor.transpose(out=ps[:, 128 * f : 128 * f + 128], in_=tile, identity=m.c.eye)
src/swinl/ln1.py:28:    V.tensor_copy(m.c.tab16[:, 0:128], m.c.tab32[:, 0:128]).then_inc(l.dve, 1)
src/swinl/ln1.py:42:            i = P.transpose(out=ps[:, 128 * t : 128 * t + p], in_=s.h[:p, t, :].rearrange("p (c f) -> p f c", f=FEATS)[:, f, :], identity=m.c.eye[:p, :p])
src/swinl/oproj.py:12:            P.matmul(ps, lhsT=m.c.eye[:n, :n], rhs=x[:n, cols], start=True, stop=False)
src/vae/config.py:4:SCALE, EPS = 0.044194174, 1e-6
src/vae/rows.py:8:        i = m.nc.tensor.transpose(out=ps[:, 128 * k : 128 * k + 128], in_=v.yt[:, k, 0:N], identity=m.c.eye)
src/vae/attend.py:45:            i = P.transpose(out=ps[:, ALL * t : ALL * t + ALL], in_=v.p[:ALL, N * (4 * c + t) : N * (4 * c + t) + N], identity=m.c.eye[:ALL, :ALL])
src/vae/second.py:18:        P.matmul(spots[o], lhsT=m.c.eye, rhs=v.xs[:, HALO:XS, o], start=False, stop=False, skip_group_check=True)
src/common/arena.py:5:    ("c_tab32", F, 428), ("c_tab16", B, 256), ("c_ones", B, 128), ("c_ones32", F, 128), ("c_eps", F, 3),
src/common/consts.py:17:    eye = np.eye(128, dtype=np.float32)
src/common/consts.py:29:    for name, t, k in (("eye", c.tab16, 0), ("flip", c.tab16, 1), ("eye32", c.tab32, 0), ("group16", c.tab32, 2)):
src/common/consts.py:31:    c.name("sel", c.tab32[:, 384:392], c.tab32)
src/common/consts.py:32:    c.name("newmask", c.tab32[:, 392:428], c.tab32)
src/common/consts.py:79:    return ps, m.nc.tensor.transpose(out=ps, in_=getattr(m.c, f"rows{k}")[:n, :], identity=m.c.eye[:n, :n])
src/common/pipes.py:28:        i = m.nc.tensor.transpose(out=ps[:, 128 * n : 128 * n + 128], in_=block, identity=m.c.eye)
src/common/pipes.py:32:        m.nc.tensor.matmul(m.bank[bank][:, 256:512], lhsT=m.c.eye, rhs=m.c.tab16[:], start=start, stop=True, skip_group_check=True)
src/common/softmax.py:7:    st, V, P, eye = m.st, m.nc.vector, m.nc.tensor, m.c.eye
src/smol135/mix.py:2:from src.smol135.config import BLOCKS, COLS, FEATS, HEADS, PAIRS
src/smol135/mix.py:30:        for h in range(HEADS):
src/smol135/mix.py:31:            i = P.matmul(m.bank[bank][:n, 2 * f : 2 * f + 2], lhsT=d.wo[:, h, 128 * f : 128 * f + n], rhs=d.mix[:, :, h], start=h == 0, stop=h == HEADS - 1)
src/smol135/config.py:1:PAIRS, BLOCKS, HEADS, FEATS = 6, 11, 9, 5
src/smol135/config.py:2:EPS = 1e-6
src/smol135/config.py:4:GROUPS = ((0, 256), (256, 512), (512, 768), (768, 960))
src/smol135/mlp.py:65:        i = P.transpose(out=ps[:, 128 * f : 128 * f + 128], in_=d.y2[:, N * f : N * f + N], identity=m.c.eye)
src/smol135/project.py:3:from src.smol135.config import EPS, FEATS, GROUPS
src/smol135/project.py:20:        for g, (a, b) in enumerate(GROUPS):
src/smol135/project.py:28:    e = st.dve(V.tensor_scalar(out=d.rs[:], in0=m.bank[banks[1]][:, 0:1], scalar1=1.0 / 576, scalar2=EPS, op0=ALU.mult, op1=ALU.add))
src/smol135/rope.py:2:from src.smol135.config import HEADS
src/smol135/rope.py:9:            last = m.nc.tensor.matmul(m.bank[bank][at : at + wide, 2 * n : 2 * n + 2], lhsT=src[rows, 64 * head : 64 * head + wide], rhs=m.c.eye[rows, rows], start=True, stop=True)
src/smol135/rope.py:17:    jobs = ((0, 1, HEADS, d.qr[0:64, :, :, 0], 1), (1, 0, HEADS, d.qr[64:128, :, :, 1], 1), (0, 10, 3, keys, 0))
~~~

This look reads the changed src/smol135/rope.py, where the failing line 9 stands: which groups and row slices does turn contract over for each n, and who reads the turned banks?

~~~text
$ cat -n src/smol135/rope.py | sed -n '1,45p'
1	from src.common.api import ALU, COPY
2	from src.smol135.config import HEADS
3	def turn(m, bank, src):
4	    for n in range(13):
5	        g, i = divmod(n, 4)
6	        parts = [(0, 128, g, i - 1)] if i else [(64, 64, g, 0)] * (n < 12) + [(0, 64, g - 1, 3)] * (n > 0)
7	        for at, wide, g, head in parts:
8	            rows = slice(32 * g, 32 * g + 2)
9	            last = m.nc.tensor.matmul(m.bank[bank][at : at + wide, 2 * n : 2 * n + 2], lhsT=src[rows, 64 * head : 64 * head + wide], rhs=m.c.eye[rows, rows], start=True, stop=True)
10	    return m.st.pe(last)
11	def run(m, banks, raw, swap):
12	    d, st, V, S, turned = m.d, m.st, m.nc.vector, m.nc.scalar, []
13	    for src, bank, there in ((d.raw, banks[0], raw), (d.swap, banks[1], swap)):
14	        st.wait("pe", there)
15	        turned.append(turn(m, bank, src))
16	    keys = d.kr[0:64, :, :].rearrange("p h b -> p b h")
17	    jobs = ((0, 1, HEADS, d.qr[0:64, :, :, 0], 1), (1, 0, HEADS, d.qr[64:128, :, :, 1], 1), (0, 10, 3, keys, 0))
18	    st.wait("act", turned[0])
19	    st.wait("dve", turned[1])
20	    for n, (half, at, heads, out, scale) in enumerate(jobs):
21	        rows = slice(64 * half, 64 * half + 64)
22	        src = lambda bank: m.bank[bank][rows, 2 * at : 2 * at + 2 * heads].rearrange("p (h b) -> p b h", b=2)
23	        tmp, trig = d.qa[rows, n, 0 : 2 * heads].rearrange("p (b h) -> p b h", b=2), d.rt[rows, :, scale, half]
24	        st.wait("dve", st.act(S.activation(out=tmp, in_=src(banks[0]), func=COPY, scale=trig[:, 0:1])))
25	        i = V.scalar_tensor_tensor(out=out, in0=src(banks[1]), scalar=trig[:, 1:2], in1=tmp, op0=ALU.mult, op1=ALU.add)
26	    return st.dve(i)
~~~

The pages 01-tensor-engine.md:433 and 01-tensor-engine-tiling.md:151 put different row tiles in different banks, and the first says that two row tiles writing one bank and quadrant unordered collide; GROUPS are three of 256 and one of 192 columns. This look reads the changed project.py: are src rows 0 to 95 fully written and finite before the turn?

~~~text
$ cat -n src/smol135/project.py | sed -n '1,42p'
1	from src.common.api import ALU, COPY, ds
2	from src.common.consts import column
3	from src.smol135.config import EPS, FEATS, GROUPS
4	from src.vae.config import N
5	def tokens(m, *there):
6	    d, st, V = m.d, m.st, m.nc.vector
7	    st.wait("dve", *there)
8	    e = st.dve(V.tensor_copy(d.x[:, 0:4, :], m.v.yt[:, :, ds(m.pid_dve * 2 + N, 2)]))
9	    st.wait("dve", e)
10	    e = st.dve(V.tensor_copy(d.x[0:64, 4, :], d.x[0:64, 0, :]))
11	    st.wait("dve", e)
12	    gain = column(m, "smol135_g_a", n=FEATS).unsqueeze(2).broadcast_to([128, FEATS, 2])
13	    h = st.dve(V.tensor_tensor(out=d.h2[:, :, 0:2], in0=d.x[:], in1=gain, op=ALU.mult))
14	    return h, st.dve(V.tensor_tensor(out=d.sq2[:, :, 0:2], in0=d.x[:], in1=d.x[:], op=ALU.mult))
15	def project(m, banks, h, squares):
16	    d, st, V, S, P, G = m.d, m.st, m.nc.vector, m.nc.scalar, m.nc.tensor, m.nc.gpsimd
17	    rows = lambda bank, g, n: m.bank[bank][32 * g : 32 * g + 32, 0:n]
18	    st.wait("pe", h)
19	    for k in range(FEATS):
20	        for g, (a, b) in enumerate(GROUPS):
21	            i = P.matmul(rows(banks[0], g, b - a), lhsT=d.h2[:, k, :], rhs=d.w3[:, k, a:b], start=k == 0, stop=k == FEATS - 1)
22	    done = st.pe(i)
23	    st.wait("pe", squares)
24	    for k in range(FEATS):
25	        for g in range(4):
26	            i = P.matmul(rows(banks[1], g, 1), lhsT=d.sq2[:, k, :], rhs=m.c.ones[:, 0:1], start=k == 0, stop=k == FEATS - 1)
27	    st.wait("dve", st.pe(i))
28	    e = st.dve(V.tensor_scalar(out=d.rs[:], in0=m.bank[banks[1]][:, 0:1], scalar1=1.0 / 576, scalar2=EPS, op0=ALU.mult, op1=ALU.add))
29	    st.wait("pool", e)
30	    e = st.pool(G.tensor_tensor(out=d.rs[:], in0=d.rs[:], in1=m.c.eps[:, 2:3], op=ALU.pow))
31	    st.wait("act", done, e)
32	    raw = st.act(S.activation(out=d.raw[:, 0:192], in_=m.bank[banks[0]][:, 0:192], func=COPY, scale=d.rs[:]))
33	    raw = st.act(S.activation(out=d.raw[0:96, 192:256], in_=m.bank[banks[0]][0:96, 192:256], func=COPY, scale=d.rs[0:96]))
34	    st.wait("dve", raw)
35	    halves = lambda t: t[0:96, :].rearrange("p (h c i) -> p h c i", c=2, i=32)
36	    for c in range(2):
37	        i = V.tensor_copy(halves(d.swap)[:, :, c, :], halves(d.raw)[:, :, 1 - c, :])
38	    swap = st.dve(i)
39	    return raw, swap, st.dve(V.tensor_copy(d.vnew[:2, :, 0, :], d.raw[96:98, 0:192].rearrange("p (h i) -> p h i", i=64)))
~~~

The project lines read d.h2 and d.sq2, whose unused columns the diff fills in src/smol135/prep.py. This look reads prep.py: are the fills before this section and do they cover columns 2 to 31 and the missing rows of w3?

~~~text
$ cat -n src/smol135/prep.py | sed -n '1,30p'
1	def run(m):
2	    d, st, G = m.d, m.st, m.nc.gpsimd
3	    st.wait("pool", m.up3, m.conv2)
4	    fills = [(d.sc[:, 11, :], -1e30)] + [(t[:], 0.0) for t in (d.vnew, d.kr, d.qr, d.h2, d.sq2, d.x, d.x1, d.part, d.parts)]
5	    fills += [(t[64:128, 4, :], 0.0) for t in (d.w3, d.wg, d.wu)]
6	    for view, value in fills:
7	        if view.shape[0] < 128:
8	            st.wait("pool", st.pool(i))
9	        i = G.memset(view, value)
10	    return st.pool(i)
~~~

The diff reads m.c.eps column 2 as the exponent of the pow and identity columns from m.c.eye. This look opens src/common/consts.py: how many rows does eye have?

~~~text
$ cat -n src/common/consts.py | sed -n '10,60p'
10	]
11	N_EARLY, N_LATE = sum(n for _, n in EARLY), sum(n for _, n in LATE)
12	EARLY_COUNT = 16 * (len(EARLY) + 2)
13	DVE, POOL = 3, 2
14	ON_ACT = 12
15	def place(m):
16	    nc = m.nc
17	    eye = np.eye(128, dtype=np.float32)
18	    group = np.kron(np.eye(8, dtype=np.float32), np.full((16, 16), 1.0 / 16, np.float32))
19	    edge = np.ones((8, 128, 2), np.float32)
20	    edge[cores.BLOCKS.index(0), :, 0] = edge[cores.LAST, :, 1] = 0.0
21	    m.edges = nc.inline_tensor(edge.reshape(1024, 2), name="edges")
22	    half = np.repeat(np.eye(2, dtype=np.float32), 64, axis=0)
23	    sign = np.where(np.arange(128) % 64 < 32, -1.0, 1.0).astype(np.float32)[:, None]
24	    halves = np.concatenate([half, half / 8, half * sign, half * sign / 8], axis=1)
25	    col = np.arange(36)
26	    mask = np.where((col[None, :] // 18 == np.arange(128)[:, None]) & (col[None, :] % 2 == 0), 0.0, -1e30).astype(np.float32)
27	    m.tables = nc.inline_tensor(np.concatenate([eye, eye[::-1], group / 16, halves, mask], axis=1), name="tables")
28	    c = m.c
29	    for name, t, k in (("eye", c.tab16, 0), ("flip", c.tab16, 1), ("eye32", c.tab32, 0), ("group16", c.tab32, 2)):
30	        c.name(name, t[:, 128 * k : 128 * k + 128], t)
31	    c.name("sel", c.tab32[:, 384:392], c.tab32)
32	    c.name("newmask", c.tab32[:, 392:428], c.tab32)
33	    m.col = {}
34	    for k, names in enumerate((EARLY, LATE)):
35	        at = 0
36	        for name, n in names:
37	            m.col[name] = k, at
38	            at += n
39	    m.vecsem, m.latesem = m.tc.alloc_semaphore("vectors"), m.tc.alloc_semaphore("late_vectors")
40	def row(m, name, n):
41	    (k, at), src = m.col[name], m.ins[name]
42	    t = getattr(m.c, f"rows{k}")
43	    if n == 1:
44	        return [(t[at : at + 1, :], dram(src, 0, [[0, 1], [0, 4], [1, 32]]))]
45	    flat = src[:] if len(src.shape) == 1 else src[0, :]
46	    whole = src.shape[-1] // 128
47	    out = [(t[at : at + whole, :], flat[0 : 128 * whole].rearrange("(r f) -> r f", f=128))]
48	    if whole < n:
49	        out += [(t[at + whole : at + n, 0:64], flat[128 * whole :].rearrange("(r f) -> r f", f=64))]
50	    return out
51	def load(m, l):
52	    nc, V = m.nc, m.nc.vector
53	    for name, n in EARLY:
54	        ((out, src),) = row(m, name, n)
55	        nc.scalar.dma_start(out=out, in_=src).then_inc(m.vecsem, 16)
56	    for k, name in enumerate(("swinl_g_a", "swinl_b_a")):
57	        nc.scalar.dma_start(out=m.s.gb16[:, k, :], in_=m.ins[name][:].rearrange("(p f) -> p f", f=6)).then_inc(m.vecsem, 16)
58	    nc.scalar.preload_act_table_set("sqrt_and_others")
59	    nc.gpsimd.memset(m.s.qz[:], 0.0).then_inc(l.pool, 1)
60	    nc.gpsimd.memset(m.s.p[:, :, 320:384], 0.0).then_inc(l.pool, 1)
~~~

The turned keys and queries go on to scores with banks 0 and 1, which project used as well. This look reads the changed scores.py: does every tile and bank it uses have a wait on its previous user?

~~~text
$ cat -n src/smol135/scores.py | sed -n '1,42p'
1	from src.common import softmax as rows
2	from src.common.api import ALU, EXP, X, XY
3	from src.smol135.config import BLOCKS, COLS, PAIRS
4	def scores(m, cached, new, *there):
5	    d, st, V, P = m.d, m.st, m.nc.vector, m.nc.tensor
6	    q = lambda j: d.qr[:, j // 3, 3 * (j % 3) : 3 * (j % 3) + 3, :].rearrange("p g c -> p (g c)")
7	    st.wait("pe", *there)
8	    for j in range(PAIRS):
9	        i = P.matmul(m.bank[new][0:2, COLS * j : COLS * j + COLS], lhsT=d.kr[:, j % 3, :], rhs=q(j), start=True, stop=True)
10	    e = st.pe(i)
11	    for j in range(PAIRS):
12	        for t in range(BLOCKS):
13	            at = 36 * t + COLS * j
14	            i = P.matmul(m.bank[cached][:, at : at + COLS], lhsT=d.kt[:, j, t, :], rhs=q(j), start=True, stop=True)
15	    old = st.pe(i)
16	    st.wait("dve", e)
17	    e = st.dve(V.tensor_tensor(out=d.sc[0:2, BLOCKS, :], in0=m.bank[new][0:2, 0:36], in1=m.c.newmask[0:2, :], op=ALU.add))
18	    st.wait("dve", e)
19	    V.tensor_reduce(out=d.nx[0:2, :], in_=d.sc[0:2, BLOCKS, :].rearrange("p (j c) -> p j c", c=2), axis=X, op=ALU.max)
20	    st.wait("dve", old)
21	    e = st.dve(V.tensor_reduce(out=d.mx[:], in_=m.bank[cached][:, 0:396].rearrange("p (t j c) -> p j t c", t=BLOCKS, c=2), axis=XY, op=ALU.max))
22	    st.wait("dve", e)
23	    return st.dve(V.tensor_tensor(out=d.mx[0:2, :], in0=d.mx[0:2, :], in1=d.nx[0:2, :], op=ALU.max))
24	def softmax(m, cached, banks, there):
25	    d, st, V, S = m.d, m.st, m.nc.vector, m.nc.scalar
26	    top, e = rows.spread_max(m, d.mx[:], 18, banks, d.m18, d.dg, there)
27	    st.wait("dve", e)
28	    st.wait("dve", st.dve(V.tensor_copy(d.mb[:], top)))
29	    spread = lambda n: d.mb[:].unsqueeze(1).unsqueeze(3).broadcast_to([128, n, 18, 2])
30	    pairs = lambda t, n: t.rearrange("p (t j c) -> p t j c", t=n, c=2)
31	    ps, out = m.bank[cached][:, 0:396], []
32	    low = st.dve(V.tensor_tensor(out=d.sc[:, 0:6, :].rearrange("p t (j c) -> p t j c", c=2), in0=pairs(ps[:, 0:216], 6), in1=spread(6), op=ALU.subtract))
33	    V.tensor_tensor(out=d.sc[:, 6:11, :].rearrange("p t (j c) -> p t j c", c=2), in0=pairs(ps[:, 216:396], 5), in1=spread(5), op=ALU.subtract)
34	    new = d.sc[:, 11:12, :].rearrange("p t (j c) -> p t j c", c=2)
35	    high = st.dve(V.tensor_tensor(out=new, in0=new, in1=spread(1), op=ALU.subtract))
36	    for h, there in enumerate((low, high)):
37	        st.wait("act", there)
38	        out.append(st.act(S.activation(out=d.e[:, 6 * h : 6 * h + 6, :], in_=d.sc[:, 6 * h : 6 * h + 6, :], func=EXP)))
39	    return out
~~~

The lines answered: GROUPS 0 to 2 fill raw rows 0 to 95, columns 0 to 255, prep.py:4 zeroes the spare columns of h2 and sq2, and the swap copy covers the same rows. The scores PE work waits for the rope event. Does contracting turn over rows 0 to 95 with selecting identity columns remove the row tiles?

All eight workers crashed, and worker 1 raised PsumBankConflict on core 0: two matmuls of src/smol135/rope.py:9 write bank 4, partitions 64 to 127, from row tiles 0 and 32 (tile size 32x64). The changed turn keeps group g in partitions 32g and 32g+1 of d.raw and d.swap, and contracts over just these two rows, so each group is another row tile of the PE array. Within one call of turn all write one bank, and PE runs different row tiles of one mode concurrently. The old code took the rows from partitions 0 and 1 for every n, hence one row tile. Groups 0 to 2 are the ones turned: n = 12 uses group g - 1 = 2.

~~~diff
--- a/src/smol135/rope.py
+++ b/src/smol135/rope.py
@@ -6,7 +6,7 @@
         parts = [(0, 128, g, i - 1)] if i else [(64, 64, g, 0)] * (n < 12) + [(0, 64, g - 1, 3)] * (n > 0)
         for at, wide, g, head in parts:
             rows = slice(32 * g, 32 * g + 2)
-            last = m.nc.tensor.matmul(m.bank[bank][at : at + wide, 2 * n : 2 * n + 2], lhsT=src[rows, 64 * head : 64 * head + wide], rhs=m.c.eye[rows, rows], start=True, stop=True)
+            last = m.nc.tensor.matmul(m.bank[bank][at : at + wide, 2 * n : 2 * n + 2], lhsT=src[0:96, 64 * head : 64 * head + wide], rhs=m.c.eye[0:96, rows], start=True, stop=True)
     return m.st.pe(last)
 def run(m, banks, raw, swap):
     d, st, V, S, turned = m.d, m.st, m.nc.vector, m.nc.scalar, []
~~~

Every turn matmul now uses partitions 0 to 95 and so the one full row tile, while columns 32g and 32g+1 of the identity select the two rows. The other rows are written and finite, so they add exact zeros. The row tile conflict should vanish, and the kernel likely passes.

~~~text
tile_stack_swinl_vae_smol135.py: 43 modules, 1655 lines
Relative error of output 0 in the simulator: 3.999e-03
Relative error of output 1 in the simulator: 4.591e-03
Relative error of output 2 in the simulator: 5.513e-03
1 passed
~~~

The fix was run again with one part left out at a time (lines of the changed kernel):
- src/smol135/rope.py:9: needed; without it: E   concourse.bass_interp.WorkerRaceCondition: Worker process crashed during simulation: 1 (exit code 1), 2 (exit code 1), 3 (exit code 1), 4 (exit code 1), 5 (exit code 1), 6 (exit code 1), 7 (exit c
- src/vae/attend.py:26: needed; without it: E   concourse.bass_interp.WorkerRaceCondition: Worker process crashed during simulation: 1 (exit code 1), 3 (exit code 1), 4 (exit code 1), 6 (exit code 1)
- src/vae/queries.py:32: needed; without it: E   concourse.bass_interp.WorkerRaceCondition: Worker process crashed during simulation: 4 (exit code 1), 7 (exit code 1), 8 (exit code 1)

## Why

The change has two faults. In src/vae/queries.py keys.flip copies key unit 5 out of bank 3 after q2, and its event is dropped; the first run names that copy, DVE #186, against a PE transpose synchronized through #184. In src/smol135/rope.py:9 matmuls of turn write bank 4 from row tiles 0 and 32 unordered, as the second run shows. With both mended the kernel passed; leaving out any edited line crashed workers again. The verdict was right; the first try left turn unchanged, whose groups lie in different row tiles. In these runs, rewriting bank 3 in attend failed when PE's waits stopped before its last Vector read and held when they reached it, and rope's matmuls into one bank failed from several row tiles and held from one.

Read before the verdict: src/vae/attend.py:1-80, src/vae/queries.py:1-40, src/swinl/mlp.py:1-80, src/swinl/mlp.py:79-110, src/common/pipes.py:1-60, src/common/order.py:1-60, src/schedule.py:18-72, docs/trainium-docs/memories/02-psum.md:180-215.
